# Will this change to a Trainium2 kernel pass its check?

The kernel runs 3 model parts in a row (unet, mamba780, pythia1b) on the 8 cores of one Trainium2 chip. It is written with Tile and Bass and kept as a source tree under src/, which a build step joins into one file. The check builds it, runs it in the instruction-level simulator with the race detector on, and compares the outputs with a reference. The source before the change passes.

## The change

~~~diff
--- a/src/common/arena.py
+++ b/src/common/arena.py
@@ -1,7 +1,7 @@
 from contextlib import contextmanager
 from src.common.kernel import BF, F32, P
 BASE, END = 16512, 229344
-SIZES = dict(CONST=8192, UW=33280, UG=23040, UA=19968, MO=9216, PK=49152, MA=27648, MW=28928, YT=7680, SPARE=5600)
+SIZES = dict(CONST=8192, UW=33280, UG=23040, UA=19968, MO=9216, PK=49152, MA=27648, MW=29568, YT=7680, SPARE=4960)
 START, _at = {}, BASE
 for _name, _size in SIZES.items():
     START[_name] = _at
--- /dev/null
+++ b/src/common/warm.py
@@ -0,0 +1,4 @@
+def warm(k, n, bank):
+    for _ in range(n):
+        k.pe.matmul(bank[:], k.sb["eye_bf"][:], k.sb["warm"][:])
+
--- a/src/mamba/config.py
+++ b/src/mamba/config.py
@@ -6,7 +6,7 @@
 CHUNKS = 10
 EXTRA = 4
 FOLD = ((0, 10, 128), (1, 11, 96), (8, 12, 16), (9, 13, 16))
-Z, U, BC, DT, WIDTH = 0, 384, 768, 1024, 1030
+Z, U, BC, DT, DT_END, WIDTH = 0, 384, 768, 1024, 1030, 1056
 EPS = 1e-5
 MASK = -(2.0**100)
 EIGHT = ("core_a", "core_b", "hbm")
--- a/src/mamba/prep.py
+++ b/src/mamba/prep.py
@@ -2,7 +2,7 @@
 from src.common.consts import repeat_table, second_table
 from src.common.kernel import ALU, BF
 from src.common.stream import RING, TURN, ring
-from src.mamba.config import FOLD, MASK
+from src.mamba.config import DT_END, FOLD, MASK
 from src.mamba.plan import L_BC, L_BCX, L_DT, L_DTX, L_U, L_UX, L_Z, L_ZX, vectors
 NVEC = 13
 def columns_begin(k):
@@ -56,11 +56,12 @@
     for i in (L_Z, L_ZX, L_U, L_UX, L_BC, L_BCX, L_DT, L_DTX):
         v.wait_ge(ring(k, i), TURN * (i // RING + 1))
     for ch in range(10):
-        v.tensor_scalar(s["win"][:, ch], s["win"][:, ch], s["gcol"][:, ch : ch + 1], None, ALU.mult).then_inc(k.sem("mp.w"), 1)
+        w = s["win"][:, ch, 0:DT_END]
+        v.tensor_scalar(w, w, s["gcol"][:, ch : ch + 1], None, ALU.mult).then_inc(k.sem("mp.w"), 1)
 def repeats(k):
     s, v = k.sb, k.dve
     v.wait_ge(k.sem("mp.w"), 10)
     for ch, x, rows in FOLD:
-        w = s["win"][0:rows, ch]
-        v.scalar_tensor_tensor(w, s["win"][0:rows, x], s["gcol"][0:rows, x : x + 1], w, ALU.mult, ALU.add).then_inc(k.sem("mp.w"), 1)
+        w = s["win"][0:rows, ch, 0:DT_END]
+        v.scalar_tensor_tensor(w, s["win"][0:rows, x, 0:DT_END], s["gcol"][0:rows, x : x + 1], w, ALU.mult, ALU.add).then_inc(k.sem("mp.w"), 1)
 
--- a/src/mamba/proj.py
+++ b/src/mamba/proj.py
@@ -1,5 +1,5 @@
 from src.common.exchange import arrival
-from src.mamba.config import CHUNKS, DT, MINE, WIDTH, Z
+from src.mamba.config import CHUNKS, DT, DT_END, MINE, Z
 from src.mamba.norm import GATHER
 def begin(k):
     for piece, value in (("A", 48), ("F", 96), ("B", 48)):
@@ -10,7 +10,7 @@
     s, pe = k.sb, k.pe
     for i in range(3):
         for ch in range(CHUNKS):
-            mm = pe.matmul(bank[:, 6 * i : 6 * i + 6], s["yT"][:, ch, 128 * i : 128 * i + 128], s["win"][:, ch, DT:WIDTH], start=(ch == 0), stop=(ch == 9))
+            mm = pe.matmul(bank[:, 6 * i : 6 * i + 6], s["yT"][:, ch, 128 * i : 128 * i + 128], s["win"][:, ch, DT:DT_END], start=(ch == 0), stop=(ch == 9))
     mm.then_inc(k.sem("mj.pe"), 1)
 def channels(k, bank, first):
     for ch in range(CHUNKS):
--- a/src/pythia/plan.py
+++ b/src/pythia/plan.py
@@ -8,7 +8,7 @@
 PLAN += pack("MA", 0, [("kp", (P, TOK, HEAD), BF)])
 PLAN += pack("UW", 0, [("wup", (P, CHUNKS, 128 * UP), BF)])
 PLAN += [("wdown", (P, UP, 2048), BF, "MW", 0), ("pwo", (P, 2, 2048), BF, "MW", 32768)]
-PLAN += pack("SPARE", 4352, [("prow", (NROWS, 128), BF), ("pcol", (P, NROWS), F32), ("rot", (64, 64), BF)])
+PLAN += pack("SPARE", 3712, [("prow", (NROWS, 128), BF), ("pcol", (P, NROWS), F32), ("rot", (64, 64), BF)])
 PLAN += pack("UA", 2560, [("xrow", (TOK, 128 * OWN), BF)])
 PLAN += pack("UA", 6400, [
     ("xh", (TOK, 128 * OWN), BF), ("xT", (P, CHUNKS, TOK), BF), ("ha", (P, CHUNKS, TOK), BF), ("hm", (P, CHUNKS, TOK), BF), ("pgain", (P, 4, CHUNKS, TOK), BF),
--- a/src/schedule.py
+++ b/src/schedule.py
@@ -1,6 +1,7 @@
 from src.common import arena, stream
 from src.common.exchange import PIECES, arrival, on_rank0_wait, sends_done
 from src.common.kernel import BF
+from src.common.warm import warm
 from src.common.tables import EXP, GELU, SILU, load_table
 from src.mamba import conv as m_conv, decay, gate, norm, output as m_output, plan as mamba, prep, proj, ssd
 from src.pythia import attention as p_attention, ffn, norm as p_norm, output as p_output, plan as pythia, prep as p_prep, qkv as p_qkv
@@ -17,24 +18,25 @@
     load.vectors(k)
     k.act.wait_ge(arrival(k, 0, "B"), 16)
     prep.dmas(k)
+    warm(k, 12, k.ps[7])
     conv.convolve1(k)
     after_gather(k, 0)
-    stream.issue(k, unet.L_C2, weights[unet.L_C2 : unet.EARLY])
-    stream.issue(k, pythia.L_KP, pythia.early(k))
+    stream.issue(k, unet.L_C2, weights[unet.L_C2 : unet.L_KS])
     conv.block2(k)
     prep.columns(k, k.ps[7])
     prep.diagonals(k)
     after_gather(k, 1)
-    stream.issue(k, unet.L_KS, weights[unet.EARLY :])
-    inputs = mamba.loads(k)
-    stream.issue(k, mamba.L_Z, inputs[0:2])
+    stream.issue(k, unet.L_KS, weights[unet.L_KS :])
+    stream.issue(k, pythia.L_KP, pythia.early(k))
+    warm(k, 12, k.ps[0])
     conv.convolve2(k)
     conv.block3(k)
     p_prep.dmas(k)
     after_gather(k, 2)
-    stream.issue(k, mamba.L_U, inputs[2:])
+    stream.issue(k, mamba.L_Z, mamba.loads(k))
     stream.issue(k, mamba.L_O, mamba.output_loads(k))
     stream.issue(k, pythia.L_K, pythia.resident(k, "k"))
+    warm(k, 14, k.ps[7])
     attention.run(k)
     conv.send(k, 3, "gB", 256)
     prep.gains(k)
@@ -42,66 +44,61 @@
     k.pe.wait_ge(k.sem("un.h"), 8)
     p_prep.columns(k, k.ps[5])
     p_prep.keys(k, (k.ps[0], k.ps[1]))
-    after_gather(k, 3)
-    stream.issue(k, pythia.L_Q, pythia.resident(k, "q"))
     output.project(k)
+    warm(k, 16, k.ps[7])
 def mamba_layer(k, y0):
     b = k.ps
     after_gather(k, 4)
-    stream.issue(k, pythia.L_V, pythia.resident(k, "vp"))
+    stream.issue(k, pythia.L_Q, pythia.resident(k, "qvp"))
     stream.issue(k, pythia.L_UP0, pythia.up(k, 0))
     stream.issue(k, pythia.L_UP1, pythia.up(k, 1))
     k.pe.wait_ge(k.sem("pk.ac"), 6)
     output.turn_rows(k)
     norm.squares(k)
     proj.begin(k)
-    got = output.send_rows(k, y0)
     proj.dt(k, b[0])
+    norm.sums(k, b[7])
     proj.channels(k, b[3], 384)
-    norm.sums(k, b[7])
-    for x in range(2):
-        proj.channels(k, b[1 + x], 768 + 128 * x)
+    proj.channels(k, b[1], 768)
+    decay.steps(k, b[0])
+    decay.cumulate(k, b[0])
+    decay.fades(k, 0, b[7])
+    proj.channels(k, b[2], 896)
+    decay.fades(k, 1, b[0])
     norm.spread(k, b[6])
-    decay.steps(k, b[0])
     m_conv.pad(k)
-    m_conv.scale(k, 2)
-    decay.cumulate(k, b[0])
-    for x in range(2):
+    for x in (2, 0, 1):
         m_conv.scale(k, x)
-    for m in (1, 2):
-        proj.channels(k, b[3 + m], 384 + 128 * m)
-    decay.fades(k, 0, b[7])
+    proj.channels(k, b[4], 512)
+    decay.fades(k, 2, b[7])
+    proj.channels(k, b[5], 640)
+    decay.fades(k, 3, b[0])
+    for x in (3, 4):
+        m_conv.scale(k, x)
+    m_conv.taps(k, 0)
+    decay.fades(k, 4, b[7])
+    m_conv.taps(k, 1)
     proj.gate(k, b[6], 2, "mn.dv", 2)
     gate.copy_z(k, 2, b[6])
-    for x in (3, 4):
-        m_conv.scale(k, x)
-    decay.fades(k, 1, b[0])
-    m_conv.taps(k, 0)
-    m_conv.taps(k, 1)
-    proj.gate(k, b[6], 1, "mg.z", 1)
-    decay.fades(k, 2, b[7])
-    gate.copy_z(k, 1, b[6])
-    m_conv.taps(k, 2)
-    decay.fades(k, 3, b[0])
-    proj.gate(k, b[6], 0, "mg.z", 2)
-    gate.copy_z(k, 0, b[6])
-    decay.fades(k, 4, b[7])
-    m_conv.taps(k, 3)
-    m_conv.taps(k, 4)
+    got = output.send_rows(k, y0)
+    for x in (2, 3, 4):
+        m_conv.taps(k, x)
     load_table(k, SILU)
     for x in range(5):
         m_conv.activate(k, x)
+    ssd.link(k, b[7])
+    proj.gate(k, b[6], 1, "mg.z", 1)
+    gate.copy_z(k, 1, b[6])
+    ssd.turn(k)
+    ssd.values(k)
     k.pe.wait_ge(k.sem("mf.ac"), 16)
     m_output.residual24(k, b[0])
-    k.pe.wait_ge(k.sem("mg.z"), 3)
-    m_output.residual(k, b[6])
+    proj.gate(k, b[6], 0, "mg.z", 2)
+    gate.copy_z(k, 0, b[6])
+    m_output.residual(k, b[3])
     k.sp.wait_ge(k.sem("mo.xp"), 1)
     k.sp.wait_ge(k.sem("mj.pe"), 9)
-    weights = pythia.last(k)
-    stream.issue(k, pythia.L_PO, weights[0:2])
-    ssd.link(k, b[7])
-    ssd.turn(k)
-    ssd.values(k)
+    stream.issue(k, pythia.L_PO, pythia.last(k)[0:2])
     gate.silu(k, 2)
     ssd.states(k, b[7], b[0])
     for c in (1, 0):
--- a/src/unet/load.py
+++ b/src/unet/load.py
@@ -34,6 +34,7 @@
     v.memset(s["ones_bf"][:], 1.0)
     v.memset(s["inv64"][:], 1.0 / 64)
     v.memset(s["neghalf"][:], -0.5)
+    v.memset(s["warm"][:], 0.0)
     v.memset(s["vec"][:, ZERO, :], 0.0)
     for g in ("gA", "gB"):
         v.memset(s[g][:, :, COL - 1 : COL], 0.0)
--- a/src/unet/plan.py
+++ b/src/unet/plan.py
@@ -48,12 +48,13 @@
     ("rec0", (P, 512), F32, "UA", 14944),
     ("rec1", (P, 128), F32, "UA", 16992),
     ("inv64", (P, 128), BF, "CONST", 3072),
+    ("warm", (P, 512), BF, "MA", 26400),
     ("neghalf", (P, 128), F32, "CONST", 3456),
     ("pt", (P, 2, 4, 512), BF, "UG", 0),
     ("ptc", (P, 4, 512), BF, "MA", 12288),
     ("yT", (P, CHUNKS, 384), BF, "YT", 0),
 ]
-L_C1, L_C2, L_Q, L_QS, L_K, EARLY, L_KS, L_V, L_VS, L_O = 0, 3, 6, 7, 8, 9, 10, 11, 12, 13
+L_C1, L_C2, L_Q, L_QS, L_K, L_KS, L_V, L_VS, L_O, EARLY = 0, 3, 6, 7, 8, 9, 10, 11, 12, 13
 LOADS = 14
 def _rows(dst, src):
     by = src.rearrange("(r q) n -> r q n", q=160)
~~~

## Review

The diff changes WIDTH in src/mamba/config.py from 1030 to 1056 and enlarges MW by 640 bytes while SPARE shrinks by as much. Which lines of src/ use WIDTH, DT_END, the MW and SPARE regions, the tile win, and the new tile warm?

~~~text
$ grep -rnE 'WIDTH|DT_END|"MW"|"SPARE"|"win"|\bwarm\b|"MA"|EARLY|SIZES|START' src
src/mamba/proj.py:2:from src.mamba.config import CHUNKS, DT, MINE, WIDTH, Z
src/mamba/proj.py:13:            mm = pe.matmul(bank[:, 6 * i : 6 * i + 6], s["yT"][:, ch, 128 * i : 128 * i + 128], s["win"][:, ch, DT:WIDTH], start=(ch == 0), stop=(ch == 9))
src/mamba/proj.py:17:        mm = k.pe.matmul(bank[:, 0:384], k.sb["win"][:, ch, first : first + 128], k.sb["yT"][:, ch], start=(ch == 0), stop=(ch == 9))
src/mamba/proj.py:22:        mm = k.pe.matmul(bank[:, 0:384], k.sb["yT"][:, ch, 128 * i : 128 * i + 128], k.sb["win"][:, ch, Z : Z + MINE], start=(ch == 0), stop=(ch == 9))
src/mamba/config.py:9:Z, U, BC, DT, WIDTH = 0, 384, 768, 1024, 1030
src/mamba/plan.py:4:from src.mamba.config import BC, CHUNKS, DT, EXTRA, MINE, OUT, OUT_A, OUT_B, U, WIDTH, Z
src/mamba/plan.py:8:PLAN += pack("MW", 0, [("win", (P, KC, WIDTH), BF)])
src/mamba/plan.py:19:PLAN += pack("MA", 0, [("sq", (P, CHUNKS, 384), BF)])
src/mamba/plan.py:20:PLAN += pack("MA", 0, [("sz", (P, 3, MINE), BF), ("mg", (P, 3, MINE), BF), ("gT", (P, 3, 384), BF), ("sqj", (P, MINE), BF)])
src/mamba/plan.py:21:PLAN += pack("MA", 7680, [("Rb", (P, 384), F32), ("uS", (P, 5, 392), BF), ("valT", (P, 3, 384), BF), ("putT", (P, 384), BF), ("getT", (P, 384), BF)])
src/mamba/plan.py:22:PLAN += pack("MA", 16992, [
src/mamba/plan.py:38:    win, w = k.sb["win"], {x: k.ins[f"mamba780_w_{x}"] for x in ("z", "u", "dt")}
src/mamba/prep.py:59:        v.tensor_scalar(s["win"][:, ch], s["win"][:, ch], s["gcol"][:, ch : ch + 1], None, ALU.mult).then_inc(k.sem("mp.w"), 1)
src/mamba/prep.py:64:        w = s["win"][0:rows, ch]
src/mamba/prep.py:65:        v.scalar_tensor_tensor(w, s["win"][0:rows, x], s["gcol"][0:rows, x : x + 1], w, ALU.mult, ALU.add).then_inc(k.sem("mp.w"), 1)
src/pythia/plan.py:4:from src.unet.plan import EARLY
src/pythia/plan.py:8:PLAN += pack("MA", 0, [("kp", (P, TOK, HEAD), BF)])
src/pythia/plan.py:10:PLAN += [("wdown", (P, UP, 2048), BF, "MW", 0), ("pwo", (P, 2, 2048), BF, "MW", 32768)]
src/pythia/plan.py:11:PLAN += pack("SPARE", 4352, [("prow", (NROWS, 128), BF), ("pcol", (P, NROWS), F32), ("rot", (64, 64), BF)])
src/pythia/plan.py:18:PLAN += pack("MA", 7680, [("rv", (P, 8, 2 * TOK), F32), ("y2row", (TOK, 2048), BF), ("po", (P, CHUNKS, TOK), F32), ("ysl", (P, 2, TOK), F32),
src/pythia/plan.py:20:L_KP = EARLY
src/schedule.py:22:    stream.issue(k, unet.L_C2, weights[unet.L_C2 : unet.EARLY])
src/schedule.py:28:    stream.issue(k, unet.L_KS, weights[unet.EARLY :])
src/common/arena.py:4:SIZES = dict(CONST=8192, UW=33280, UG=23040, UA=19968, MO=9216, PK=49152, MA=27648, MW=28928, YT=7680, SPARE=5600)
src/common/arena.py:5:START, _at = {}, BASE
src/common/arena.py:6:for _name, _size in SIZES.items():
src/common/arena.py:7:    START[_name] = _at
src/common/arena.py:18:    assert byte <= SIZES[region], (region, name, byte)
src/common/arena.py:22:        k.sb[name] = k.nc.alloc_sbuf_tensor_at(name, list(shape), dtype, offset=START[region] + byte)
src/unet/plan.py:53:    ("ptc", (P, 4, 512), BF, "MA", 12288),
src/unet/plan.py:56:L_C1, L_C2, L_Q, L_QS, L_K, EARLY, L_KS, L_V, L_VS, L_O = 0, 3, 6, 7, 8, 9, 10, 11, 12, 13
~~~

The grep showed win at MW byte 0 and tiles in MA in src/mamba/plan.py, src/pythia/plan.py and src/unet/plan.py, while wdown and pwo lie at MW bytes 0 and 32768. Which tiles of src/mamba/plan.py and which DMA loads share those regions?

~~~text
$ cat -n src/mamba/plan.py | sed -n '1,75p'
1	from concourse import bass
2	from src.common.arena import pack
3	from src.common.kernel import BF, F32, P
4	from src.mamba.config import BC, CHUNKS, DT, EXTRA, MINE, OUT, OUT_A, OUT_B, U, WIDTH, Z
5	from src.unet.plan import LOADS as UNET_LOADS
6	KC = CHUNKS + EXTRA
7	PLAN = pack("CONST", 4096, [("tri", (P, 128), F32), ("ones_f", (P, 128), F32), ("mask4", (P, 512), BF), ("mask_f", (P, 512), F32)])
8	PLAN += pack("MW", 0, [("win", (P, KC, WIDTH), BF)])
9	PLAN += pack("CONST", 1632, [("tri_bf", (P, 128), BF), ("dah", (P, 18), BF), ("dal", (P, 18), BF), ("gT24", (P, 3, 24), BF)])
10	PLAN += pack("MO", 0, [("wom", (P, 24, OUT), BF)])
11	PLAN += pack("UG", 0, [("G", (P, 24, 384), BF)])
12	PLAN += pack("UA", 6400, [
13	    ("E", (P, 18, 128), BF), ("vald", (P, 3, MINE), BF), ("vald2", (P, 2, MINE), BF), ("S1", (P, MINE), BF), ("S2", (P, MINE), BF),
14	    ("ysum", (P, 2, MINE), F32)])
15	PLAN += pack("UA", 19456, [("wcol", (P, 10), BF), ("sel", (P, 4, OUT_B), BF)])
16	PLAN += pack("UG", 18432, [
17	    ("link", (P, 384), BF), ("put2", (P, 2, 128), BF), ("y1a", (P, 3, OUT_A), BF), ("y1b", (P, 3, OUT_B), BF), ("xb", (P, 3, OUT_B), BF),
18	    ("G24", (P, 24, 24), BF), ("ssg24", (24, 8), F32), ("y24", (24, OUT), BF), ("x24", (24, OUT), BF)])
19	PLAN += pack("MA", 0, [("sq", (P, CHUNKS, 384), BF)])
20	PLAN += pack("MA", 0, [("sz", (P, 3, MINE), BF), ("mg", (P, 3, MINE), BF), ("gT", (P, 3, 384), BF), ("sqj", (P, MINE), BF)])
21	PLAN += pack("MA", 7680, [("Rb", (P, 384), F32), ("uS", (P, 5, 392), BF), ("valT", (P, 3, 384), BF), ("putT", (P, 384), BF), ("getT", (P, 384), BF)])
22	PLAN += pack("MA", 16992, [
23	    ("dg", (P, 20, 128), BF), ("dskip", (P, 3, 128), BF), ("mvrow", (17, 128), BF), ("trow", (4, 640), BF), ("brow3", (1, 18), BF),
24	    ("gcol", (P, 17), F32), ("tapc", (P, 20), F32), ("b18", (P, 18), F32), ("skc", (P, 3), F32), ("rst", (P, 3), F32),
25	    ("dx", (P, 18), F32), ("dl", (P, 18), F32), ("dt", (P, 18), F32), ("da", (P, 18), F32), ("na", (P, 6), F32), ("nrl", (P, 18), F32),
26	    ("tot", (P, 18), F32), ("er", (P, 18), F32), ("de", (P, 18), F32), ("et", (P, 18), F32), ("ssq", (P, 3), F32),
27	    ("ssg", (P, 8, 3), F32), ("rs", (P, 3), F32), ("rs24", (24, 1), F32), ("selx", (P, 4, OUT_B), F32)])
28	FIRST = UNET_LOADS
29	L_Z, L_ZX, L_U, L_UX, L_BC, L_BCX, L_DT, L_DTX, L_O = range(FIRST, FIRST + 9)
30	LOADS = FIRST + 9
31	def _rows(dst, src):
32	    by = src.rearrange("(r q) n -> r q n", q=160)
33	    return [(dst[:, 0:8], src.rearrange("(r q) n -> q r n", q=160)[0:128])] + [(dst[:, 8 + h], by[:, 128 + h : 160 : 2]) for h in range(2)]
34	def _extra(dst, src):
35	    last = src[1408:1440].rearrange("(c h) n -> c h n", h=2)
36	    return [(dst[:, 10], src[1280:1408]), (dst[0:96, 11], src[1440:1536]), (dst[0:16, 12:14], last)]
37	def loads(k):
38	    win, w = k.sb["win"], {x: k.ins[f"mamba780_w_{x}"] for x in ("z", "u", "dt")}
39	    mine = w["u"][:, bass.ds(k.rank(k.sp) * MINE, MINE)]
40	    out = []
41	    for at, n, src in ((Z, MINE, w["z"]), (U, MINE, mine), (BC, 256, w["u"][:, 3072:3328]), (DT, 6, w["dt"])):
42	        out += [_rows(win[:, :, at : at + n], src[0:1280]), _extra(win[:, :, at : at + n], src)]
43	    return out
44	def output_loads(k):
45	    w, rank = k.sb["wom"], k.rank(k.sp)
46	    by = k.ins["mamba780_w_o"].rearrange("(k p) n -> p k n", p=128)
47	    a, b = by[:, :, bass.ds(rank * OUT_A, OUT_A)], by[:, :, bass.ds(rank * OUT_B + 1280, OUT_B)]
48	    return [[(w[:, 0:12, 0:OUT_A], a[:, 0:12]), (w[:, 12:24, 0:OUT_A], a[:, 12:24]), (w[:, :, OUT_A:OUT], b)]]
49	def vectors(k):
50	    s, ins = k.sb, {x: k.ins[f"mamba780_{x}"] for x in ("g_a", "taps", "dt_bias", "a_log", "skip", "g_o")}
51	    g, r = ins["g_a"], s["mvrow"]
52	    by = g[0:1280].rearrange("(r q) -> r q", q=160)
53	    out = [(r[0:8, :], by[:, 0:128], False)]
54	    out += [(r[8 + h : 9 + h, :].rearrange("o (r c) -> o r c", r=8), by[:, 128 + h : 160 : 2].unsqueeze(0), True) for h in range(2)]
55	    out += [(r[10:11, :], g[1280:1408].unsqueeze(0), False), (r[11:12, 0:96], g[1440:1536].unsqueeze(0), False)]
56	    out += [(r[12 + h : 13 + h, 0:16], g[1408 + h : 1440 : 2].unsqueeze(0), True) for h in range(2)]
57	    out += [(r[14:17, :], ins["g_o"].rearrange("(m p) -> m p", p=128), False)]
58	    mine = ins["taps"][:, bass.ds(k.rank(k.act) * MINE, MINE)]
59	    out += [(s["trow"][:, 0:384], mine, False), (s["trow"][:, 384:640], ins["taps"][:, 3072:3328], False)]
60	    return out + [(s["brow3"][:, 6 * i : 6 * i + 6], ins[x].unsqueeze(0), False) for i, x in enumerate(("dt_bias", "a_log", "skip"))]
~~~

In src/mamba/plan.py lines 22-27 place twenty-five tiles from MA byte 16992 up, ending in selx, close to the new warm tile at byte 26400 for 1024 bytes. How does pack align, does arena.py check overlaps, and where does selx end?

~~~text
$ cat -n src/common/arena.py | sed -n '1,40p'
1	from contextlib import contextmanager
2	from src.common.kernel import BF, F32, P
3	BASE, END = 16512, 229344
4	SIZES = dict(CONST=8192, UW=33280, UG=23040, UA=19968, MO=9216, PK=49152, MA=27648, MW=28928, YT=7680, SPARE=5600)
5	START, _at = {}, BASE
6	for _name, _size in SIZES.items():
7	    START[_name] = _at
8	    _at += _size
9	assert _at <= END, _at
10	def pack(region, byte, tensors):
11	    rows = []
12	    for name, shape, dtype in tensors:
13	        size = 2 if dtype == BF else 4
14	        for n in shape[1:]:
15	            size *= n
16	        rows.append((name, shape, dtype, region, byte))
17	        byte += (size + 31) // 32 * 32
18	    assert byte <= SIZES[region], (region, name, byte)
19	    return rows
20	def place(k, plan):
21	    for name, shape, dtype, region, byte in plan:
22	        k.sb[name] = k.nc.alloc_sbuf_tensor_at(name, list(shape), dtype, offset=START[region] + byte)
23	def banks(k):
24	    for i in range(8):
25	        k.ps[i] = k.nc.alloc_psum_tensor(f"bank{i}", [P, 512], F32)
26	@contextmanager
27	def section(k, name, dram=()):
28	    k.sb.touched, k.ps.touched, done = frozenset(), frozenset(), {}
29	    with k.tc.tile_critical(name=name, done=done):
30	        yield
31	        fins = {k.sem(f"{name}.{e}"): eng for e, eng in (("pe", k.pe), ("act", k.act), ("dve", k.dve), ("pool", k.pool), ("sp", k.sp))}
32	        tiles = [t[:] for t in (*(k.sb[n] for n in sorted(k.sb.touched)), *(k.ps[i] for i in sorted(k.ps.touched)), *dram)]
33	        for fin, eng in fins.items():
34	            eng.nop().then_inc(fin, 1)
35	            done[(fin, 1)] = tiles
~~~

The listing of src/mamba/plan.py names selx, sel, OUT_A and OUT_B. What are the values, which engine writes selx and reads it, and which lines touch the neighbours rs24 and ssg, and eye_bf?

~~~text
$ grep -rnE 'selx|OUT_B\b.*=|OUT_A.*=|\bsel\b|^TOK|^HEAD|^UP\b|TOK.*= |eye_bf|ssg"\]|rs24' src
src/mamba/config.py:2:HEADS, HEAD = 6, 64
src/mamba/config.py:4:OUT_A, OUT_B = 160, 32
src/mamba/output.py:11:            mm = pe.matmul(bank[:, OUT_B * c : OUT_B * c + OUT_B], s["yT"][:, ch, 128 * c : 128 * c + 128], s["sel"][:, i], start=(i == 0), stop=(i == 3))
src/mamba/output.py:16:    s, pe, b, eye = k.sb, k.pe, bank[:].bitcast(BF), k.sb["eye_bf"]
src/mamba/output.py:20:        mm = pe.matmul(bank[0:24, 128 : 128 + OUT_B], s["yT"][:, ch, 360:384], s["sel"][:, i], start=(i == 0), stop=(i == 3))
src/mamba/output.py:41:    scale(k, s["rs24"][:], s["ssg24"][:], k.sem("mo.dv24"), 3, k.sem("mo.pool24"))
src/mamba/output.py:44:    v.scalar_tensor_tensor(s["y24"][:], bank[0:24, 0:OUT], s["rs24"][:], s["x24"][:], ALU.mult, ALU.add).then_inc(k.sem("mo.dv24"), 1)
src/mamba/output.py:53:    scale(k, k.sb["rs"][:, c : c + 1], k.sb["ssg"][:, :, c], k.sem("mo.dv"), 6 - 2 * c, k.sem("mo.pool"))
src/mamba/decay.py:49:    pe.matmul(bank[:, 0 : 128 * n], s["eye_bf"][:], s["mask4"][:, 0 : 128 * n], start=True, stop=False)
src/mamba/gate.py:30:        mm = pe.transpose(b[:, 128 * m : 128 * m + 128], s["mg"][:, c, 128 * m : 128 * m + 128], s["eye_bf"][:])
src/mamba/gate.py:51:    p.remote_dma_broadcast_einops(s["ssg"][:], s["ssq"][:], repeat="R p i -> S p R i", **how)
src/mamba/plan.py:15:PLAN += pack("UA", 19456, [("wcol", (P, 10), BF), ("sel", (P, 4, OUT_B), BF)])
src/mamba/plan.py:27:    ("ssg", (P, 8, 3), F32), ("rs", (P, 3), F32), ("rs24", (24, 1), F32), ("selx", (P, 4, OUT_B), F32)])
src/mamba/ssd.py:23:    b4, b5, eye = k.ps[4][:].bitcast(BF), k.ps[5][:].bitcast(BF), s["eye_bf"]
src/mamba/prep.py:22:    k.act.dma_start(out=k.sb["selx"][:].rearrange("p i n -> p (i n)"), in_=mine).then_inc(ld, 16)
src/mamba/prep.py:25:    eye, b = s["eye_bf"], bank[:].bitcast(BF)
src/mamba/prep.py:45:    v.tensor_copy(s["sel"][:], s["selx"][:]).then_inc(dv, 1)
src/mamba/prep.py:50:        v.tensor_scalar(s["dg"][:, i], s["eye_bf"][:], s["tapc"][:, i : i + 1], None, ALU.mult)
src/mamba/prep.py:52:        mm = v.tensor_scalar(s["dskip"][:, m], s["eye_bf"][:], s["skc"][:, m : m + 1], None, ALU.mult)
src/pythia/norm.py:21:        mm = k.pe.transpose(bank[:].bitcast(BF)[:, TOK * ch : TOK * ch + TOK], k.sb[src][:, 128 * ch : 128 * ch + 128], k.sb["eye_bf"][0:TOK, 0:TOK])
src/pythia/config.py:1:TOK, CH, PAST, HEAD, FF = 24, 2048, 128, 256, 8192
src/pythia/config.py:4:UP = FF // 8 // 128
src/pythia/attention.py:13:            mm = pe.matmul(bank_t[:, b : b + 1], s["kT"][:, m, b], qk[:, 0, m, b : b + 1], start=(b + m == 0), stop=(b == TOK - 1 and m == 1), skip_group_check=True)
src/pythia/attention.py:19:        pe.matmul(bank[0:TOK, PAST : PAST + 1], s["prod"][:, m], s["ones_f"][:, 0:1], start=(m == 0), stop=(m == 1))
src/pythia/attention.py:37:    pe.transpose(bank_p[:].bitcast(BF)[:, 0:TOK], s["pe1"][:, 0:PAST], s["eye_bf"][0:TOK, 0:TOK]).then_inc(ap, 1)
src/pythia/ffn.py:12:            mm = pe.matmul(bank[:, TOK * j : TOK * j + TOK], s["wup"][:, ch, 128 * j : 128 * j + 128], s["hm"][:, ch], start=(ch == 0), stop=(ch == 15))
src/pythia/qkv.py:13:            mm = pe.matmul(bank[:, TOK * m : TOK * m + TOK], s[w][:, ch, 128 * m : 128 * m + 128], s["ha"][:, ch], start=(ch == 0), stop=(ch == 15))
src/pythia/prep.py:19:    pe.transpose(b[:, 0:NROWS], s["prow"][:], s["eye_bf"][0:NROWS, 0:NROWS]).then_inc(k.sem("pp.pe"), 1)
src/pythia/prep.py:37:            mm = pe.transpose(bank[:, 128 * i : 128 * i + 128], s["kp"][:, b0 + i, 128 * m : 128 * m + 128], s["eye_bf"][:])
src/unet/output.py:33:    bank, eye = k.ps[0][:].bitcast(BF), s["eye_bf"]
src/unet/plan.py:8:    ("eye_bf", (P, 128), BF, "CONST", 2560),
src/unet/attention.py:32:        mm = k.pe.matmul(bank[base : base + 64, 128 * i : 128 * i + 128], lhs, k.sb["eye_bf"][:], tile_position=(0, base))
src/unet/load.py:42:    v.tensor_copy(s["eye_bf"][:], s["eye"][:]).then_inc(dv, 1)
src/unet/load.py:45:    wide, fold, cols, eye = k.ps[0][:].bitcast(BF), k.ps[1][:].bitcast(BF), k.ps[2][:].bitcast(BF), s["eye_bf"]
src/unet/load.py:62:    cols, eye = k.ps[2][:].bitcast(BF), s["eye_bf"]
~~~

pack rounds each tile up to 32 bytes and asserts region size but no overlap; from byte 16992 the rounded sizes of plan.py lines 23-27 reach 25920 before selx, whose 4*32*4 = 512 bytes end at 26432, past warm's start 26400. When does prep.py line 22 load selx, and when is it read?

~~~text
$ cat -n src/mamba/prep.py | sed -n '1,67p'
1	from concourse import bass
2	from src.common.consts import repeat_table, second_table
3	from src.common.kernel import ALU, BF
4	from src.common.stream import RING, TURN, ring
5	from src.mamba.config import FOLD, MASK
6	from src.mamba.plan import L_BC, L_BCX, L_DT, L_DTX, L_U, L_UX, L_Z, L_ZX, vectors
7	NVEC = 13
8	def columns_begin(k):
9	    k.dve.memset(k.sb["prow"][:], 0.0)
10	    k.dve.memset(k.sb["mvrow"][:], 0.0).then_inc(k.sem("mp.dv"), 1)
11	def dmas(k):
12	    ld = k.sem("mp.ld")
13	    table = k.nc.inline_tensor(second_table(MASK), name="second_table")
14	    pick = k.nc.inline_tensor(repeat_table().reshape(8 * 128, 128), name="repeat_table")
15	    k.act.wait_ge(k.sem("mp.dv"), 1)
16	    for dst, src, slow in vectors(k):
17	        k.act.dma_start(out=dst, in_=src, allow_slow_non_contiguous=slow).then_inc(ld, 16)
18	    k.act.dma_start(out=k.sb["tri"][:], in_=table[:, 0:128]).then_inc(ld, 16)
19	    k.act.dma_start(out=k.sb["ones_f"][:], in_=table[:, 128:256]).then_inc(ld, 16)
20	    k.act.dma_start(out=k.sb["mask_f"][:], in_=table[:, 256:768]).then_inc(ld, 16)
21	    mine = pick[bass.ds(k.rank(k.act) * 128, 128), :]
22	    k.act.dma_start(out=k.sb["selx"][:].rearrange("p i n -> p (i n)"), in_=mine).then_inc(ld, 16)
23	def columns(k, bank):
24	    s, pe, v, tp, dv = k.sb, k.pe, k.dve, k.sem("mp.pe"), k.sem("mp.dv")
25	    eye, b = s["eye_bf"], bank[:].bitcast(BF)
26	    pe.wait_ge(k.sem("mp.ld"), 16 * (NVEC + 4))
27	    pe.transpose(b[:, 0:17], s["mvrow"][:], eye[0:17, 0:17])
28	    for m in range(5):
29	        pe.transpose(b[:, 32 + 4 * m : 36 + 4 * m], s["trow"][:, 128 * m : 128 * m + 128], eye[0:4, 0:4])
30	    pe.matmul(bank[:, 64:82], s["ones_bf"][0:1, :], s["brow3"][:]).then_inc(tp, 1)
31	    v.memset(s["wcol"][:], 1.0)
32	    v.wait_ge(tp, 1)
33	    v.tensor_copy(s["mask4"][:], s["mask_f"][:]).then_inc(dv, 1)
34	    v.tensor_copy(s["gcol"][:], b[:, 0:17]).then_inc(dv, 1)
35	    v.tensor_copy(s["tapc"][:], b[:, 32:52]).then_inc(dv, 1)
36	    v.tensor_copy(s["b18"][:], bank[:, 64:82]).then_inc(dv, 1)
37	    v.wait_ge(dv, 5)
38	    v.tensor_copy(s["skc"][0:64, :], s["b18"][0:64, 12:18:2])
39	    v.tensor_copy(s["skc"][64:128, :], s["b18"][64:128, 13:18:2]).then_inc(dv, 1)
40	    v.wait_ge(dv, 6)
41	    v.memset(s["wcol"][:, 0:1], 2.0)
42	    v.memset(s["wcol"][0:96, 1:2], 2.0)
43	    v.memset(s["wcol"][0:16, 8:10], 2.0)
44	    v.tensor_copy(s["tri_bf"][:], s["tri"][:])
45	    v.tensor_copy(s["sel"][:], s["selx"][:]).then_inc(dv, 1)
46	def diagonals(k):
47	    s, v = k.sb, k.dve
48	    v.wait_ge(k.sem("mp.dv"), 7)
49	    for i in range(20):
50	        v.tensor_scalar(s["dg"][:, i], s["eye_bf"][:], s["tapc"][:, i : i + 1], None, ALU.mult)
51	    for m in range(3):
52	        mm = v.tensor_scalar(s["dskip"][:, m], s["eye_bf"][:], s["skc"][:, m : m + 1], None, ALU.mult)
53	    mm.then_inc(k.sem("mp.dv"), 1)
54	def gains(k):
55	    s, v = k.sb, k.dve
56	    for i in (L_Z, L_ZX, L_U, L_UX, L_BC, L_BCX, L_DT, L_DTX):
57	        v.wait_ge(ring(k, i), TURN * (i // RING + 1))
58	    for ch in range(10):
59	        v.tensor_scalar(s["win"][:, ch], s["win"][:, ch], s["gcol"][:, ch : ch + 1], None, ALU.mult).then_inc(k.sem("mp.w"), 1)
60	def repeats(k):
61	    s, v = k.sb, k.dve
62	    v.wait_ge(k.sem("mp.w"), 10)
63	    for ch, x, rows in FOLD:
64	        w = s["win"][0:rows, ch]
65	        v.scalar_tensor_tensor(w, s["win"][0:rows, x], s["gcol"][0:rows, x : x + 1], w, ALU.mult, ALU.add).then_inc(k.sem("mp.w"), 1)
~~~

The diff calls prep.dmas just before the first warm, and memsets warm in src/unet/load.py ahead of the lines that copy eye_bf. Which engine stands where there, which semaphores does the vector engine raise after the memset, and what does the tensor engine wait for?

~~~text
$ cat -n src/unet/load.py | sed -n '1,75p'
1	from concourse import bass
2	from src.common.kernel import ALU, BF
3	from src.common.tables import SILU, load_table
4	from src.common.consts import first_table
5	from src.unet.config import COL, POS, S1, TIME, VECTORS, ZERO
6	NV = len(VECTORS)
7	def dmas(k):
8	    s, ins, ld, lv = k.sb, k.ins, k.sem("in.x"), k.sem("in.v")
9	    table = k.nc.inline_tensor(first_table(), name="first_table")
10	    k.act.dma_start(out=s["eye"][:], in_=table[:, 0:128]).then_inc(ld, 16)
11	    k.pool.remote_dma_hostgen_rebase()
12	    k.sp.dma_start(out=s["xt"][:], in_=ins["unet_x"].rearrange("(i p) c -> p i c", p=128)).then_inc(ld, 16)
13	    k.sp.dma_start(out=s["groups_f"][:], in_=table[:, 128:640]).then_inc(k.sem("in.g"), 16)
14	    for i, name in enumerate(VECTORS):
15	        row = ins[f"unet_{name}"]
16	        row = row if name == "time" else row.unsqueeze(0)
17	        k.act.dma_start(out=s["vrow"][i : i + 1, :], in_=row).then_inc(k.sem("in.v1") if i < 2 else lv, 16)
18	    load_table(k, SILU)
19	    odd = k.rank(k.act) % 2
20	    for i, x in enumerate("qk"):
21	        row = ins[f"unet_b_{x}"].unsqueeze(0)
22	        k.act.dma_start(out=s["brow"][2 * i : 2 * i + 1, :], in_=row[:, bass.ds(odd * 192, 128)]).then_inc(lv, 16)
23	        for half in (0, 64):
24	            k.act.dma_start(out=s["brow"][2 * i + 1 : 2 * i + 2, half : half + 64], in_=row[:, 128:192]).then_inc(lv, 16)
25	    row = ins["unet_b_v"].unsqueeze(0)
26	    k.act.dma_start(out=s["brv"][:, 0:128], in_=row[:, bass.ds(odd * 192, 128)]).then_inc(lv, 16)
27	    k.act.dma_start(out=s["brv"][:, 128:160], in_=row[:, bass.ds(odd * 32 + 128, 32)]).then_inc(lv, 16)
28	def four(k, n):
29	    src = k.sb["vrow"][0:n, 128:160].unsqueeze(1).to_broadcast([n, 4, 32])
30	    return k.dve.tensor_copy(k.sb["vrow4"][0:n].rearrange("p (j c) -> p j c", j=4), src)
31	def turn(k):
32	    s, v, pe = k.sb, k.dve, k.pe
33	    ld, dv, tp = k.sem("in.x"), k.sem("in.dv"), k.sem("in.pe")
34	    v.memset(s["ones_bf"][:], 1.0)
35	    v.memset(s["inv64"][:], 1.0 / 64)
36	    v.memset(s["neghalf"][:], -0.5)
37	    v.memset(s["vec"][:, ZERO, :], 0.0)
38	    for g in ("gA", "gB"):
39	        v.memset(s[g][:, :, COL - 1 : COL], 0.0)
40	        v.memset(s[g][:, :, COL + POS : COL + POS + 1], 0.0)
41	    v.wait_ge(ld, 32)
42	    v.tensor_copy(s["eye_bf"][:], s["eye"][:]).then_inc(dv, 1)
43	    v.wait_ge(k.sem("in.v1"), 32)
44	    four(k, 2).then_inc(dv, 1)
45	    wide, fold, cols, eye = k.ps[0][:].bitcast(BF), k.ps[1][:].bitcast(BF), k.ps[2][:].bitcast(BF), s["eye_bf"]
46	    pe.wait_ge(dv, 1)
47	    for i in range(4):
48	        pe.transpose(wide[:, 128 * i : 128 * i + 128], s["xt"][:, i, 0:128], eye[:])
49	    for i in range(4):
50	        mm = pe.transpose(fold[32 * i : 32 * i + 32, 0:128], s["xt"][:, i, 128:160], eye[:], tile_position=(0, 32 * i))
51	    mm.then_inc(tp, 1)
52	    pe.wait_ge(dv, 2)
53	    pe.transpose(cols[:, 0:2], s["vrow"][0:2, 0:128], eye[0:2, 0:2])
54	    pe.transpose(cols[:, 16:18], s["vrow4"][0:2], eye[0:2, 0:2]).then_inc(tp, 1)
55	    v.wait_ge(tp, 2)
56	    for tile in range(2):
57	        v.tensor_copy(s["vec"][:, 0:2, tile], cols[:, 16 * tile : 16 * tile + 2]).then_inc(dv, 1)
58	    v.wait_ge(k.sem("in.g"), 16)
59	    v.tensor_copy(s["groups"][:], s["groups_f"][:]).then_inc(dv, 1)
60	def vectors(k):
61	    s, v, pe, dv, tp = k.sb, k.dve, k.pe, k.sem("in.dv"), k.sem("in.pe")
62	    cols, eye = k.ps[2][:].bitcast(BF), s["eye_bf"]
63	    v.wait_ge(k.sem("in.v"), 16 * (NV - 2 + 8))
64	    four(k, NV).then_inc(dv, 1)
65	    pe.wait_ge(dv, 6)
66	    pe.transpose(cols[:, 0:NV], s["vrow"][0:NV, 0:128], eye[0:NV, 0:NV])
67	    pe.transpose(cols[:, 16 : 16 + NV], s["vrow4"][0:NV], eye[0:NV, 0:NV])
68	    pe.transpose(cols[:, 32:36], s["brow"][:], eye[0:4, 0:4])
69	    pe.matmul(k.ps[3][:, 0:160], s["ones_bf"][0:1, :], s["brv"][:]).then_inc(tp, 1)
70	    v.wait_ge(tp, 3)
71	    for tile in range(2):
72	        v.tensor_copy(s["vec"][:, 2:NV, tile], cols[:, 16 * tile + 2 : 16 * tile + NV]).then_inc(dv, 1)
73	    v.tensor_copy(s["bcol"][:], cols[:, 32:36])
74	    v.tensor_copy(s["bvb"][:], k.ps[3][:, 0:160]).then_inc(dv, 1)
75	    v.wait_ge(dv, 9)
~~~

The diff shows only hunks of src/schedule.py, and the order on each engine around prep.dmas, warm and after_gather decides whether the accesses to warm and selx are ordered. What stands on the tensor engine and the ACT queue between the loads and the first warm?

~~~text
$ cat -n src/schedule.py | sed -n '1,60p'
1	from src.common import arena, stream
2	from src.common.exchange import PIECES, arrival, on_rank0_wait, sends_done
3	from src.common.kernel import BF
4	from src.common.tables import EXP, GELU, SILU, load_table
5	from src.mamba import conv as m_conv, decay, gate, norm, output as m_output, plan as mamba, prep, proj, ssd
6	from src.pythia import attention as p_attention, ffn, norm as p_norm, output as p_output, plan as pythia, prep as p_prep, qkv as p_qkv
7	from src.unet import attention, conv, load, output, plan as unet
8	def after_gather(k, n):
9	    k.sp.wait_ge(arrival(k, n, "B"), 16 * (n // 2 + 1))
10	def unet_layer(k):
11	    load.dmas(k)
12	    weights = unet.loads(k)
13	    stream.issue(k, 0, weights[0 : unet.L_C2])
14	    load.turn(k)
15	    prep.columns_begin(k)
16	    conv.block1(k)
17	    load.vectors(k)
18	    k.act.wait_ge(arrival(k, 0, "B"), 16)
19	    prep.dmas(k)
20	    conv.convolve1(k)
21	    after_gather(k, 0)
22	    stream.issue(k, unet.L_C2, weights[unet.L_C2 : unet.EARLY])
23	    stream.issue(k, pythia.L_KP, pythia.early(k))
24	    conv.block2(k)
25	    prep.columns(k, k.ps[7])
26	    prep.diagonals(k)
27	    after_gather(k, 1)
28	    stream.issue(k, unet.L_KS, weights[unet.EARLY :])
29	    inputs = mamba.loads(k)
30	    stream.issue(k, mamba.L_Z, inputs[0:2])
31	    conv.convolve2(k)
32	    conv.block3(k)
33	    p_prep.dmas(k)
34	    after_gather(k, 2)
35	    stream.issue(k, mamba.L_U, inputs[2:])
36	    stream.issue(k, mamba.L_O, mamba.output_loads(k))
37	    stream.issue(k, pythia.L_K, pythia.resident(k, "k"))
38	    attention.run(k)
39	    conv.send(k, 3, "gB", 256)
40	    prep.gains(k)
41	    prep.repeats(k)
42	    k.pe.wait_ge(k.sem("un.h"), 8)
43	    p_prep.columns(k, k.ps[5])
44	    p_prep.keys(k, (k.ps[0], k.ps[1]))
45	    after_gather(k, 3)
46	    stream.issue(k, pythia.L_Q, pythia.resident(k, "q"))
47	    output.project(k)
48	def mamba_layer(k, y0):
49	    b = k.ps
50	    after_gather(k, 4)
51	    stream.issue(k, pythia.L_V, pythia.resident(k, "vp"))
52	    stream.issue(k, pythia.L_UP0, pythia.up(k, 0))
53	    stream.issue(k, pythia.L_UP1, pythia.up(k, 1))
54	    k.pe.wait_ge(k.sem("pk.ac"), 6)
55	    output.turn_rows(k)
56	    norm.squares(k)
57	    proj.begin(k)
58	    got = output.send_rows(k, y0)
59	    proj.dt(k, b[0])
60	    proj.channels(k, b[3], 384)
~~~

selx is loaded by prep.py line 22 on the ACT queue, after ACT's waits for gather 0 (schedule.py line 18) and mp.dv (prep.py line 15); load.py puts warm's memset before that increment, and no wait in schedule.py lines 18-20 stands between the first warm and that load. How do the docs report a race?

~~~text
$ grep -rnE '[Rr]ace.detect|detect_race|data race|[Uu]ninitialized|another tensor|other tensor|[Oo]verlap.*(alloc|tensor)|stale' docs
(library or docs, not printed)
~~~

Beside the overlap, warm writes ps[7] and ps[0] and passes neither start nor stop to matmul, from the diff. Which lines of src/unet use banks 7 and 0, or mp.ld?

~~~text
$ grep -rnE 'ps\[|banks?\b.*=.*\bps\b|mp\.ld|b\[7\]' src/unet
src/unet/output.py:10:            mm = pe.matmul(k.ps[2][:, a:b], s["wo"][:, ch, 0:128], g[:, ch, COL + a : COL + b], start=(first and ch == 0), stop=(last and ch == 7), skip_group_check=True)
src/unet/output.py:22:            mm = pe.matmul(k.ps[3][32 * j : 32 * j + 32, 0:128], s["wo"][:, ch, 128:160], g[:, ch, at : at + 128],
src/unet/output.py:26:    v.scalar_tensor_tensor(s["x0"][:], k.ps[2][:], vec[:, BO, 0:1], s["xn0"][:], ALU.add, ALU.add).then_inc(y, 1)
src/unet/output.py:28:    v.scalar_tensor_tensor(s["x1"][:], k.ps[3][:, 0:128], vec[:, BO, 1:2], s["xn1"][:], ALU.add, ALU.add).then_inc(y, 1)
src/unet/output.py:33:    bank, eye = k.ps[0][:].bitcast(BF), s["eye_bf"]
src/unet/conv.py:44:    wide, fold = k.ps[0][:].bitcast(BF)[:, 0:512], k.ps[1][:].bitcast(BF)[:, 0:128]
src/unet/conv.py:55:    convolve(k, 0, k.sb["wc1"], L_C1, k.sb["gA"], k.ps[4], k.ps[5])
src/unet/conv.py:58:    wide, fold = k.ps[4][:], k.ps[5][:, 0:128]
src/unet/conv.py:67:    convolve(k, 1, k.sb["wc2"], L_C2, k.sb["gB"], k.ps[2], k.ps[3])
src/unet/conv.py:71:    for a, (out, bank, x) in enumerate((("xn0", k.ps[2][:], "x0"), ("xn1", k.ps[3][:, 0:128], "x1"))):
src/unet/attention.py:9:    lo, hi = (k.ps[b] for b in RING[t % 2])
src/unet/attention.py:28:        v.tensor_reduce(k.sb["negm"][:, head, col : col + 1], k.ps[bank][:], AXIS.X, ALU.max, negate=True).then_inc(k.sem("un.mx"), 1)
src/unet/attention.py:55:        mm = scores_t(k, k.ps[b], slice(0, 512), 64 * i, s["k0"][:, r], s["q0"][:], s["mrow"][:])
src/unet/attention.py:59:        a.copy(s["mrowc"][:], k.ps[6][:, 0:256]).then_inc(ex, 1)
src/unet/attention.py:62:        a.activation(s["pt"][:, i, rt], k.ps[b][:], ACT.Exp).then_inc(ex, 1)
src/unet/attention.py:69:            bank, cols = k.ps[TURNED[pair][half]], slice(256 * rt, 256 * rt + 256)
src/unet/attention.py:74:        src = k.ps[TURNED[pair][half]][:].rearrange("p (r t) -> p r t", r=2)
src/unet/attention.py:83:            mm = k.pe.matmul(k.ps[bank][64 * head : 64 * head + 64, :], val, k.sb["pt"][:, head, rt], start=(rt == 0), stop=(rt == 3),
src/unet/attention.py:92:                mm = k.pe.matmul(k.ps[bank][32 * j : 32 * j + 32, 0:128], val, k.sb["ptc"][:, rt, 128 * j : 128 * j + 128],
src/unet/attention.py:97:    rec, mixed, sums, h = (("rec0", k.ps[0][:], k.ps[1][:], "h0"), ("rec1", k.ps[6][:, 0:128], k.ps[7][:, 0:128], "h1"))[i]
src/unet/attention.py:124:    minus_max(k, k.ps[0], ((0, 0, range(4)), (64, 1, range(4))), 8)
src/unet/attention.py:126:    k.act.copy(k.sb["mrow"][:], k.ps[0][:]).then_inc(k.sem("un.ex"), 1)
src/unet/attention.py:133:    minus_max(k, k.ps[6], ((0, 2, (0, 1)), (64, 2, (2, 3))), 12)
src/unet/load.py:45:    wide, fold, cols, eye = k.ps[0][:].bitcast(BF), k.ps[1][:].bitcast(BF), k.ps[2][:].bitcast(BF), s["eye_bf"]
src/unet/load.py:62:    cols, eye = k.ps[2][:].bitcast(BF), s["eye_bf"]
src/unet/load.py:69:    pe.matmul(k.ps[3][:, 0:160], s["ones_bf"][0:1, :], s["brv"][:]).then_inc(tp, 1)
src/unet/load.py:74:    v.tensor_copy(s["bvb"][:], k.ps[3][:, 0:160]).then_inc(dv, 1)
src/unet/qkv.py:10:    pe, w, g, bank = k.pe, k.sb["wq"], k.sb["gA"], k.ps[0]
src/unet/qkv.py:25:        mm = k.pe.matmul(k.ps[1][:], k.sb["wk"][:, ch, 0:128], k.sb["gA"][:, ch, COL : COL + 512], start=(ch == 0), stop=(ch == 9))
src/unet/qkv.py:32:            mm = k.pe.matmul(k.ps[3][64 * half : 64 * half + 64, 0:256], k.sb["wq"][:, ch, 128:192], k.sb["gA"][:, ch, at : at + 256],
src/unet/qkv.py:39:            mm = k.pe.matmul(k.ps[2][half : half + 64, :], k.sb["wk"][:, ch, 128:192], k.sb["gA"][:, ch, COL : COL + 512],
src/unet/qkv.py:46:        out = k.ps[4 + t // 3][:, 160 * (t % 3) : 160 * (t % 3) + 160]
src/unet/qkv.py:55:    a.activation(s["q0"][:], k.ps[0][:], ACT.Identity, bias=s["bcol"][:, 0:1], scale=0.125).then_inc(qa, 1)
src/unet/qkv.py:57:    a.activation(s["ks"][:], k.ps[2][:], ACT.Identity, bias=s["bcol"][:, 3:4]).then_inc(qa, 1)
src/unet/qkv.py:59:    v.tensor_scalar(s["k0"][:], k.ps[1][:], s["bcol"][:, 2:3], None, ALU.add).then_inc(qd, 1)
src/unet/qkv.py:61:    v.tensor_scalar(s["qs"][:], k.ps[3][:, 0:256], 0.125, s["bcol"][:, 1:2], ALU.mult, ALU.add).then_inc(qd, 1)
src/unet/qkv.py:66:    v.tensor_tensor(s["v0"][:, 0:3], k.ps[4][:, 0:480].rearrange("p (t c) -> p t c", t=3), bias, ALU.add)
src/unet/qkv.py:68:    v.tensor_tensor(s["v0"][:, 3], k.ps[5][:, 0:160], s["bvb"][:], ALU.add).then_inc(k.sem("un.qd"), 1)
~~~

docs/trainium-docs/memories/02-psum.md line 206 says the race detector judges PSUM by bank and quadrant, so warm's banks matter; the grep found no mp.ld in src/unet. Which waits does src/unet/conv.py put on the tensor engine and ACT in block1, and could they order warm with selx's load?

~~~text
$ cat -n src/unet/conv.py | sed -n '1,80p'
1	from src.common.exchange import PIECES, arrival, gather160
2	from src.common.groupnorm import DVE_STEPS, combine, moments
3	from src.common.kernel import ACT, ALU, BF
4	from src.common.stream import RING, TURN, ring
5	from src.unet.config import B1, B2, BA, CHUNKS, COL, CUT, G1, G2, GA, S1, S2, ZERO
6	from src.unet.plan import L_C1, L_C2
7	def convolve(k, c, w, first, g, wide, fold):
8	    pe, cv = k.pe, k.sem("un.cv")
9	    def taps(chunks, a, b, begin, end):
10	        for j in range(3):
11	            i = first + j
12	            pe.wait_ge(ring(k, i), TURN * (i // RING + 1))
13	            for ch in chunks:
14	                at = COL - 1 + j
15	                mm = pe.matmul(wide[:, a:b], w[:, ch, j, 0:128], g[:, ch, at + a : at + b], start=(begin and j + ch == 0),
16	                               stop=(end and j == 2 and ch == 7), skip_group_check=True)
17	        return mm
18	    pe.wait_ge(arrival(k, c, "A"), 16)
19	    taps(range(8), 0, 256, True, False)
20	    pe.wait_ge(arrival(k, c, "F"), 32)
21	    taps((8, 9), 0, 512, False, False)
22	    pe.wait_ge(arrival(k, c, "B"), 16)
23	    taps(range(8), 256, 512, False, True).then_inc(cv, 1)
24	    for j in range(3):
25	        for ch in range(CHUNKS):
26	            for q in range(4):
27	                at = COL - 1 + j + 128 * q
28	                mm = pe.matmul(fold[32 * q : 32 * q + 32, 0:128], w[:, ch, j, 128:160], g[:, ch, at : at + 128],
29	                               start=(j + ch == 0), stop=(j * CHUNKS + ch == 29), tile_position=(0, 32 * q))
30	    mm.then_inc(cv, 1)
31	def activate(k, n, src0, src1, func):
32	    s, a, h = k.sb, k.act, k.sem("un.h")
33	    if n:
34	        a.wait_ge(k.sem("agl"), PIECES * n)
35	    a.wait_ge(k.sem("gn.dv"), DVE_STEPS * n + 18)
36	    a.activation(s["h0"][:], src0, func, bias=s["gn_bi"][:, 0:1], scale=s["gn_sc"][:, 0:1]).then_inc(h, 1)
37	    a.wait_ge(k.sem("gn.dv"), DVE_STEPS * n + 19)
38	    a.activation(s["h1"][:], src1, func, bias=s["gn_bi"][:, 1:2], scale=s["gn_sc"][:, 1:2]).then_inc(h, 1)
39	def send(k, n, buf, cut):
40	    k.pool.wait_ge(k.sem("un.h"), 2 * n + 2)
41	    gather160(k, n, k.sb[buf], COL, k.sb["h0"][:], k.sb["h1"], cut)
42	def block1(k):
43	    s, vec, v, a = k.sb, k.sb["vec"], k.dve, k.act
44	    wide, fold = k.ps[0][:].bitcast(BF)[:, 0:512], k.ps[1][:].bitcast(BF)[:, 0:128]
45	    v.wait_ge(k.sem("in.dv"), 5)
46	    moments(k, 0, 0, wide, vec[:, ZERO])
47	    moments(k, 0, 1, fold, vec[:, ZERO])
48	    combine(k, 0, vec[:, G1], vec[:, B1], vec[:, ZERO])
49	    a.wait_ge(k.sem("gn.dv"), 7)
50	    a.copy(s["x0"][:], wide)
51	    a.copy(s["x1"][:], fold)
52	    activate(k, 0, wide, fold, ACT.Silu)
53	    send(k, 0, "gA", CUT)
54	def convolve1(k):
55	    convolve(k, 0, k.sb["wc1"], L_C1, k.sb["gA"], k.ps[4], k.ps[5])
56	def block2(k):
57	    vec, v, cv = k.sb["vec"], k.dve, k.sem("un.cv")
58	    wide, fold = k.ps[4][:], k.ps[5][:, 0:128]
59	    v.wait_ge(k.sem("in.dv"), 10)
60	    for a, src in enumerate((wide, fold)):
61	        v.wait_ge(cv, 1 + a)
62	        moments(k, 1, a, src, vec[:, S1])
63	    combine(k, 1, vec[:, G2], vec[:, B2], vec[:, S1])
64	    activate(k, 1, wide, fold, ACT.Silu)
65	    send(k, 1, "gB", CUT)
66	def convolve2(k):
67	    convolve(k, 1, k.sb["wc2"], L_C2, k.sb["gB"], k.ps[2], k.ps[3])
68	def block3(k):
69	    s, vec, v, cv, dv = k.sb, k.sb["vec"], k.dve, k.sem("un.cv"), k.sem("un.res")
70	    v.wait_ge(k.sem("un.h"), 2)
71	    for a, (out, bank, x) in enumerate((("xn0", k.ps[2][:], "x0"), ("xn1", k.ps[3][:, 0:128], "x1"))):
72	        v.wait_ge(cv, 3 + a)
73	        v.scalar_tensor_tensor(s[out][:], bank, vec[:, S2, a : a + 1], s[x][:], ALU.add, ALU.add).then_inc(dv, 1)
74	        v.wait_ge(dv, 1 + a)
75	        moments(k, 2, a, s[out][:], vec[:, ZERO])
76	    combine(k, 2, vec[:, GA], vec[:, BA], vec[:, ZERO])
77	    activate(k, 2, s["xn0"][:], s["xn1"][:], ACT.Identity)
78	    send(k, 2, "gA", 256)
~~~

Where do the libraries define the race detector's errors for SBUF, and what do they call a read that meets an unordered write?

~~~text
$ grep -rnE 'RaceCondition|class .*Race|PsumBankConflict|UninitializedRead|uninit.*read|clobber|foreign|owner.*tensor' lib/concourse
(library or docs, not printed)
~~~

conv.py lines 18-23 hold PE only on gather and weight-ring counts after the first warm, and lines 49-52 run on ACT ahead of the loads; neither orders warm with selx. race_detector.pyi has RaceCondition at 41. The diff renumbers loads and reorders stream.issue: does the ring in stream.py, named by prep.py line 4, stay consistent?

~~~text
$ cat -n src/common/stream.py | sed -n '1,50p'
1	RING = 8
2	TURN = 48
3	def ring(k, i):
4	    return k.sem(f"w{i % RING}")
5	def issue(k, first, loads):
6	    for i, parts in enumerate(loads, first):
7	        assert len(parts) == 3
8	        if i >= RING:
9	            k.sp.wait_ge(ring(k, i), TURN * (i // RING))
10	        for dst, src in parts:
11	            k.sp.dma_start(out=dst, in_=src).then_inc(ring(k, i), 16)
~~~

stream.py lines 8-11 make SP wait for the previous load of a ring slot before it issues the next, so that order waits only on DMA completions; the tensors' list order in src/unet/plan.py was not seen. The open risk is warm against selx.

## Verdict

1. The change adds warm at MA byte 26400 (1024 bytes), widens win, moves SPARE and reorders loads and projections.
2. win takes 14*1056*2 = 29568 bytes, exactly the new MW. SPARE starts 640 bytes later and prow's offset falls by 640, so its address stays.
3. MA: mamba/plan.py 22-27 start at 16992. With arena.py line 17 rounding to 32, dg to trow end at 24416, the tiles up to rs24 at 25920, and selx (4*32*4 = 512) at 26432. Thus warm shares its first 32 bytes with selx. Nothing in arena.py checks overlap.
4. Writer: prep.py line 22 loads selx by DMA on the ACT queue, after mp.dv. The memset of warm precedes mp.dv's increment on DVE, so that pair is ordered.
5. Reader: the first warm, twelve PE matmuls, follows prep.dmas. PE's first wait on mp.ld is likely prep.columns line 26, later in PE order; src/unet has no mp.ld. ACT's wait for gather 0 rests on block1, not on the matmuls. Neither direction is ordered: RaceCondition. This risk weighs most, and it likely fires.
6. The later warms read selx's bytes after mp.ld, but the race likely stops the run first.
7. Ring: stream.py line 9 waits only on DMA completions. The order of unet loads, the bank reuse by warm and the mamba reorder stay open, weighed lower.

Forecast: data race.

## The check

~~~text
tile_stack_unet_mamba780_pythia1b.py: 35 modules, 1701 lines
E   concourse.bass_interp.WorkerRaceCondition: Worker process crashed during simulation: 1 (exit code 1), 2 (exit code 1), 3 (exit code 1), 4 (exit code 1), 5 (exit code 1), 6 (exit code 1), 7 (exit code 1), 8 (exit code 1)
E   Worker 1 raised bass_rust.RaceCondition: Single-core race (core 0)
E   WRITE(timed_kernel/selx_207) without proper synchronization with prior op READ(timed_kernel/warm_140) which is PE instruction #34, but this WRITE is only synchronized with PE instructions through #18. The current op is SDMA packets on HWDGE queue of Activation (qActDynamicHW) engines 0,1,2,3,4,5,6,7,8,9,10,11,12,13,14,15 (#35 on engine 0).
E   Prior Instruction I-422 :  PE Matmult out=[dt.float32@bank7_set:[[512, 128], [1, 512]]] in=[dt.bfloat16@timed_kernel/warm_140_set:[[512, 128], [1, 512]], dt.bfloat16@timed_kernel/eye_bf_97_set:[[128, 128], [1, 128]]] start_tensor_calc=True stop_tensor_calc=True tile_size=(128, 128) tile_position=(0, 0)  layer=timed_kernel
E   Current Instruction I-410 : ACT DMACopy out=[dt.float32@timed_kernel/selx_207_set:[[128, 128], [1, 128]], R64[Activation_bcreg0_lo:Activation_bcreg0_hi]] in=[dt.float32@repeat_table_set:R[Activation_tmp_4724][[128, 128], [1, 128]], R64[Activation_bcreg0_lo:Activation_bcreg0_hi]] queue=qActDynamicHW mode=Copy oob_is_err=True cce_op=AluOpType.bypass single_packet=False ant_dge_precooked=True  update:S[mp_ld]+=16 layer=timed_kernel
E   Prior READ AP: PhysicalAccessPattern(ap=[[512, 128], [1, 512]], offset=0, dtype=dt.bfloat16, dynamic_ap_info=None, memref='timed_kernel/warm_140', memsetref='timed_kernel/warm_140_set', shape_register=None, bass_ap=None)
E   Current WRITE AP: PhysicalAccessPattern(ap=[[128, 128], [1, 128]], offset=0, dtype=dt.float32, dynamic_ap_info=None, memref='timed_kernel/selx_207', memsetref='timed_kernel/selx_207_set', shape_register=None, bass_ap=None)
E   Shadow view of prior READ:138
E   Shadow view of current WRITE:293
E   Prior Instruction Traceback:
E     File "test_sim_stack_unet_mamba780_pythia1b.py", line 1161, in test_tile_stack_unet_mamba780_pythia1b
E       _rtest()
E     File "test_sim_stack_unet_mamba780_pythia1b.py", line 867, in test_tile_stack_unet_mamba780_pythia1b
E       _ret = tile_stack_unet_mamba780_pythia1b_kernel(tc, ins, outs)
E     File "src/main.py:9, in tile_stack_unet_mamba780_pythia1b_kernel
E       schedule__run(common_kernel__Kernel(tc, ins, outs))
E     File "src/schedule.py:174, in schedule__run
E       schedule__unet_layer(k)
E     File "src/schedule.py:21, in schedule__unet_layer
E       common_warm__warm(k, 12, k.ps[7])
E     File "src/common/warm.py:3, in common_warm__warm
E       k.pe.matmul(bank[:], k.sb["eye_bf"][:], k.sb["warm"][:])
E   Current Instruction Traceback:
E     File "test_sim_stack_unet_mamba780_pythia1b.py", line 1161, in test_tile_stack_unet_mamba780_pythia1b
E       _rtest()
E     File "test_sim_stack_unet_mamba780_pythia1b.py", line 867, in test_tile_stack_unet_mamba780_pythia1b
E       _ret = tile_stack_unet_mamba780_pythia1b_kernel(tc, ins, outs)
E     File "src/main.py:9, in tile_stack_unet_mamba780_pythia1b_kernel
E       schedule__run(common_kernel__Kernel(tc, ins, outs))
E     File "src/schedule.py:174, in schedule__run
E       schedule__unet_layer(k)
E     File "src/schedule.py:20, in schedule__unet_layer
E       mamba_prep__dmas(k)
E     File "src/mamba/prep.py:22, in mamba_prep__dmas
E       k.act.dma_start(out=k.sb["selx"][:].rearrange("p i n -> p (i n)"), in_=mine).then_inc(ld, 16)
E   caused by RuntimeError: in instruction I-410: OpDebugInfo(OpDebugInfoData { op_name: None, tensorizer_id: None, filename: Some("tile_stack_unet_mamba780_pythia1b.py"), lineno: Some(604), bass_funcname: Some("mamba_prep__dmas"), kernel_name: Some("test_tile_stack_unet_mamba780_pythia1b:timed_kernel"), 
E   (The other workers' errors are in this exception's `raised`, and on stderr.)
1 failed
~~~

## Finding the cause

The output names selx's DMA write at prep.py line 22 against the read of warm by PE at warm.py line 3, with the write ordered only after PE's instructions up to 18. From the diff's hunk in src/pythia/plan.py, which of its tiles reach MA above byte 26432?

~~~text
$ cat -n src/pythia/plan.py | sed -n '1,60p'
1	from src.common.arena import pack
2	from src.common.kernel import BF, F32, P
3	from src.mamba.plan import LOADS as MAMBA_LOADS
4	from src.unet.plan import EARLY
5	from src.pythia.config import CHUNKS, HEAD, NROWS, OWN, TOK, UP
6	PLAN = pack("PK", 0, [("kT", (P, 2, TOK, 128), BF), ("pwq", (P, CHUNKS, HEAD), BF), ("pwk", (P, CHUNKS, HEAD), BF), ("pwv", (P, CHUNKS, HEAD), BF),
7	                      ("vp", (P, TOK, HEAD), BF)])
8	PLAN += pack("MA", 0, [("kp", (P, TOK, HEAD), BF)])
9	PLAN += pack("UW", 0, [("wup", (P, CHUNKS, 128 * UP), BF)])
10	PLAN += [("wdown", (P, UP, 2048), BF, "MW", 0), ("pwo", (P, 2, 2048), BF, "MW", 32768)]
11	PLAN += pack("SPARE", 3712, [("prow", (NROWS, 128), BF), ("pcol", (P, NROWS), F32), ("rot", (64, 64), BF)])
12	PLAN += pack("UA", 2560, [("xrow", (TOK, 128 * OWN), BF)])
13	PLAN += pack("UA", 6400, [
14	    ("xh", (TOK, 128 * OWN), BF), ("xT", (P, CHUNKS, TOK), BF), ("ha", (P, CHUNKS, TOK), BF), ("hm", (P, CHUNKS, TOK), BF), ("pgain", (P, 4, CHUNKS, TOK), BF),
15	    ("pt1", (P, CHUNKS, TOK), BF), ("qk", (P, 2, 2, TOK), BF), ("vT", (P, 2, TOK), F32), ("prod", (P, 2, TOK), F32), ("sS", (P, TOK), F32),
16	    ("pe1", (TOK, 130), BF), ("pT", (P, TOK), BF), ("dg2", (TOK, 2, TOK), F32), ("rp", (P, 2, TOK), F32), ("mixT", (P, 2, TOK), BF),
17	    ("upb", (P, UP, TOK), F32), ("hid", (P, UP, TOK), BF), ("eye8", (P, 128), BF)])
18	PLAN += pack("MA", 7680, [("rv", (P, 8, 2 * TOK), F32), ("y2row", (TOK, 2048), BF), ("po", (P, CHUNKS, TOK), F32), ("ysl", (P, 2, TOK), F32),
19	                          ("y2s", (TOK, HEAD), BF), ("lnst", (TOK, 24), F32), ("lnmv", (TOK, 2), F32), ("lnr", (TOK, 1), F32), ("smx", (TOK, 4), F32)])
20	L_KP = EARLY
21	L_K, L_Q, L_V, L_VP, L_UP0, L_UP1, L_PO, L_DN0, L_DN1 = range(MAMBA_LOADS, MAMBA_LOADS + 9)
22	def _thirds(dst, src, cuts):
23	    return [(dst[:, a:b], src[:, a:b]) for a, b in zip(cuts, cuts[1:])]
24	def _rows(x):
25	    return x.rearrange("(k p) n -> p k n", p=128)
26	def early(k):
27	    past = k.ins["pythia1b_k_past"].rearrange("b o s e -> s (b o) e")
28	    return [_thirds(k.sb["kp"], past, (0, 8, 16, 24))]
29	def resident(k, names):
30	    past = k.ins["pythia1b_v_past"].rearrange("b o s e -> s (b o) e")
31	    return [_thirds(k.sb["vp"], past, (0, 8, 16, 24)) if x == "p" else _thirds(k.sb[f"pw{x}"], _rows(k.ins[f"pythia1b_w_{x}"]), (0, 6, 11, 16)) for x in names]
32	def up(k, half):
33	    cuts = (0, 3, 6, 8) if half == 0 else (8, 11, 14, 16)
34	    return [_thirds(k.sb["wup"], _rows(k.ins["pythia1b_w_up"]), cuts)]
35	def last(k):
36	    o, dn = _rows(k.ins["pythia1b_w_o"]), _rows(k.ins["pythia1b_w_down"])
37	    w = k.sb["pwo"]
38	    out = [[(w[:, 0], o[:, 0]), (w[:, 1, 0:1024], o[:, 1, 0:1024]), (w[:, 1, 1024:2048], o[:, 1, 1024:2048])]]
39	    return out + [_thirds(k.sb["wdown"], dn, cuts) for cuts in ((0, 2, 3, 4), (4, 6, 7, 8))]
~~~

From the diff, warm is placed in src/unet/plan.py, and the loads are renumbered there. Which tiles does this plan hold beside warm, in which regions, and do any reach MA bytes from 26432 up?

~~~text
$ cat -n src/unet/plan.py | sed -n '1,80p'
1	from concourse import bass
2	from src.common.kernel import BF, F32, P
3	from src.unet.config import CHUNKS, MINE, PITCH
4	PLAN = [
5	    ("eye", (P, 128), F32, "CONST", 0),
6	    ("groups", (P, 512), BF, "CONST", 512),
7	    ("groups_f", (P, 512), F32, "UA", 14944),
8	    ("eye_bf", (P, 128), BF, "CONST", 2560),
9	    ("ones_bf", (P, 128), BF, "CONST", 2816),
10	    ("wc1", (P, CHUNKS, 3, MINE), BF, "UW", 0),
11	    ("wc2", (P, CHUNKS, 3, MINE), BF, "UW", 9600),
12	    ("wq", (P, CHUNKS, 192), BF, "UW", 19200),
13	    ("wk", (P, CHUNKS, 192), BF, "UW", 23040),
14	    ("wv", (P, CHUNKS, MINE), BF, "UW", 26880),
15	    ("wo", (P, CHUNKS, MINE), BF, "UW", 30080),
16	    ("gA", (P, CHUNKS, PITCH), BF, "UG", 0),
17	    ("gB", (P, CHUNKS, PITCH), BF, "UG", 11520),
18	    ("xt", (P, 4, MINE), BF, "UA", 0),
19	    ("x0", (P, 512), BF, "UA", 1280),
20	    ("x1", (P, 128), BF, "UA", 2304),
21	    ("xn0", (P, 512), F32, "UA", 2560),
22	    ("xn1", (P, 128), F32, "UA", 4608),
23	    ("h0", (P, 512), BF, "UA", 5120),
24	    ("h1", (P, 128), BF, "UA", 6144),
25	    ("vrow", (16, MINE), BF, "UA", 6400),
26	    ("vrow4", (16, 128), BF, "UA", 6720),
27	    ("vec", (P, 11, 2), F32, "UA", 6976),
28	    ("gn_st", (P, 12), F32, "UA", 7072),
29	    ("gn_mv", (P, 4), F32, "UA", 7136),
30	    ("gn_gm", (P, 4), F32, "UA", 7168),
31	    ("gn_hi", (P, 4), BF, "CONST", 1536),
32	    ("gn_lo", (P, 4), BF, "CONST", 1568),
33	    ("gn_ms", (P, 2), F32, "CONST", 1600),
34	    ("gn_sc", (P, 2), F32, "UA", 7200),
35	    ("gn_bi", (P, 2), F32, "UA", 7232),
36	    ("brow", (4, 128), BF, "UA", 7264),
37	    ("brv", (1, MINE), BF, "UA", 7520),
38	    ("bcol", (P, 4), F32, "UA", 7840),
39	    ("bvb", (P, MINE), F32, "UA", 7872),
40	    ("q0", (P, 512), BF, "UA", 8512),
41	    ("k0", (P, 512), BF, "UA", 9536),
42	    ("qs", (P, 256), BF, "UA", 10560),
43	    ("ks", (P, 512), BF, "UA", 11072),
44	    ("v0", (P, 4, MINE), BF, "UA", 12096),
45	    ("negm", (P, 3, 4), BF, "UA", 13376),
46	    ("mrow", (P, 512), BF, "UA", 13408),
47	    ("mrowc", (P, 256), BF, "UA", 14432),
48	    ("rec0", (P, 512), F32, "UA", 14944),
49	    ("rec1", (P, 128), F32, "UA", 16992),
50	    ("inv64", (P, 128), BF, "CONST", 3072),
51	    ("warm", (P, 512), BF, "MA", 26400),
52	    ("neghalf", (P, 128), F32, "CONST", 3456),
53	    ("pt", (P, 2, 4, 512), BF, "UG", 0),
54	    ("ptc", (P, 4, 512), BF, "MA", 12288),
55	    ("yT", (P, CHUNKS, 384), BF, "YT", 0),
56	]
57	L_C1, L_C2, L_Q, L_QS, L_K, L_KS, L_V, L_VS, L_O, EARLY = 0, 3, 6, 7, 8, 9, 10, 11, 12, 13
58	LOADS = 14
59	def _rows(dst, src):
60	    by = src.rearrange("(r q) n -> r q n", q=160)
61	    return [(dst[:, 0:8], src.rearrange("(r q) n -> q r n", q=160)[0:128])] + [(dst[:, 8 + h], by[:, 128 + h : 160 : 2]) for h in range(2)]
62	def loads(k):
63	    s, w = k.sb, {x: k.ins[f"unet_w_{x}"] for x in ("c1", "c2", "q", "k", "v", "o")}
64	    odd = k.rank(k.sp) % 2
65	    out = [_rows(s[f"w{c}"][:, :, j], w[c][j]) for c in ("c1", "c2") for j in range(3)]
66	    for x in "qk":
67	        out.append(_rows(s[f"w{x}"][:, :, 0:128], w[x][:, bass.ds(odd * 192, 128)]))
68	        out.append(_rows(s[f"w{x}"][:, :, 128:192], w[x][:, 128:192]))
69	    out.append(_rows(s["wv"][:, :, 0:128], w["v"][:, bass.ds(odd * 192, 128)]))
70	    out.append(_rows(s["wv"][:, :, 128:160], w["v"][:, bass.ds(odd * 32 + 128, 32)]))
71	    by = w["o"].rearrange("(k q) n -> q k n", q=320)
72	    last = w["o"].rearrange("(k q) n -> k q n", q=320)[:, 128:192].rearrange("k (x h) n -> k x (h n)", h=2)
73	    wo = s["wo"]
74	    out.append([(wo[:, 0:8:2], by[0:128]), (wo[:, 1:8:2], by[192:320]), (wo[:, 8:10].rearrange("p h n -> p (h n)"), last)])
75	    assert len(out) == LOADS - 1
76	    return out
~~~

In those two plans MA from 26432 up holds nothing but warm itself: ptc ends at 16384 and the pythia tiles in MA end below that, so 26432 fits warm up to 27456. From schedule.py, combine in block3 precedes the third warm on ps[7]: which lines make PE wait, and which banks does combine use?

~~~text
$ grep -rnE 'pe\.|ps\[|gn\.dv|gn\.pe|def |DVE_STEPS' src/common/groupnorm.py
2:DVE_STEPS = 19
4:def moments(k, n, a, src, shift):
5:    v, dv, at = k.dve, k.sem("gn.dv"), DVE_STEPS * n + 6 * a
20:    k.pe.wait_ge(dv, at + 6)
21:    bank = k.ps[6]
25:            mm = k.pe.matmul(bank[:, 2 * b : 2 * b + 2], block, term[:, two], start=(a + b == 0 and term is hi),
28:        mm.then_inc(k.sem("gn.pe"), 1)
29:def combine(k, n, gain, bias, shift):
30:    v, dv, at = k.dve, k.sem("gn.dv"), DVE_STEPS * n + 12
33:    v.wait_ge(k.sem("gn.pe"), n + 1)
34:    v.tensor_scalar(gm[:], k.ps[6][:, 0:4], 1.0 / SIZE, None, ALU.mult).then_inc(dv, 1)
~~~

groupnorm.py lines 20-28 make PE wait on gn.dv and use ps[6], so the group sums that precede combine hold PE after the vector engine's earlier work before the third warm; that bank is apart from ps[7]. This run asks whether moving warm past selx's end cures the race and whether another fault shows.

The race detector reports that the write of selx by the ACT queue's DMA (src/mamba/prep.py line 22) lacks order with the read of warm by PE instruction 34 (src/common/warm.py line 3, called at src/schedule.py line 21). src/unet/plan.py line 51, added by the change, puts warm at MA byte 26400 for 1024 bytes. src/mamba/plan.py lines 22-27, with pack rounding each tile to 32 bytes, put selx at 25920 for 512 bytes, so both own bytes 26400 to 26431. The DMA waits on mp.dv and gather 0, neither of which comes after the matmuls, and the first warm waits on no mp.ld. pack asserts only that a region is not exceeded, and warm is a lone row outside pack, so the build let it pass.

~~~diff
--- a/src/unet/plan.py
+++ b/src/unet/plan.py
@@ -48,7 +48,7 @@
     ("rec0", (P, 512), F32, "UA", 14944),
     ("rec1", (P, 128), F32, "UA", 16992),
     ("inv64", (P, 128), BF, "CONST", 3072),
-    ("warm", (P, 512), BF, "MA", 26400),
+    ("warm", (P, 512), BF, "MA", 26432),
     ("neghalf", (P, 128), F32, "CONST", 3456),
     ("pt", (P, 2, 4, 512), BF, "UG", 0),
     ("ptc", (P, 4, 512), BF, "MA", 12288),
~~~

The race between selx and warm should disappear, since warm then holds bytes 26432 to 27455, past selx's last byte and inside MA's 27648. The kernel likely passes; the reordered mamba layer and the bank reuse by the warm calls have been checked only in part.

~~~text
tile_stack_unet_mamba780_pythia1b.py: 35 modules, 1701 lines
E   concourse.bass_interp.WorkerRaceCondition: Worker process crashed during simulation: 1 (exit code 1), 2 (exit code 1), 3 (exit code 1), 4 (exit code 1), 5 (exit code 1), 6 (exit code 1), 7 (exit code 1), 8 (exit code 1)
E   Worker 1 raised bass_rust.PsumBankConflict: PSUM bank conflict (core 0): DVE READ(bank0) and the earlier PE WRITE(bank0) both use PSUM bank 0, partitions 0-31, and nothing orders them: the earlier instruction is PE instruction #1011 and engine DVE is only synchronized with PE instructions through #987. Two engines may not access one 2048-byte PSUM bank within the same 32-partition quadrant at the same time, reads included and whether or not their bytes overlap (here partitions 0-127 on PE and 0-23 on DVE): the bank is one single-ported RAM per partition and the hardware does not arbitrate. On trn2 the NEFF runs to completion and NRT reports TRAINIUM_NC_ERROR_TYPE_PSUM_COLLISION (NRT_EXEC_COMPLETED_WITH_ERR, code 1004), a colliding read can return corrupted data and a colliding Activation or DVE write is mostly dropped; measured for every pairing of a PE write, an Activation read or write and a DVE read or write in one block, clean across quadrants and across banks. Order the two with a semaphore wait, or put them on different banks. (neuron-cc's scheduler fences such pairs, in a 
E   Prior Instruction I-2310 :  PE Matmult out=[dt.float32@bank0_set:[[512, 128], [1, 384]]] in=[dt.bfloat16@timed_kernel/vald2_158_set+384:[[768, 128], [1, 384]], dt.bfloat16@timed_kernel/put2_165_set+128:[[256, 128], [1, 128]]] start_tensor_calc=True stop_tensor_calc=True tile_size=(128, 128) tile_position=(0, 0)  update:S[ms_pe]++1 layer=timed_kernel
E   Current Instruction I-2265 : DVE TensorCopy wait:S[mo_pe24]>=1 out=[dt.bfloat16@timed_kernel/x24_172_set:[[192, 24], [1, 160]]] in=[dt.bfloat16@bank0_set:[[1024, 24], [1, 160]]]  layer=timed_kernel
E   Prior WRITE AP: PhysicalAccessPattern(ap=[[512, 128], [1, 384]], offset=0, dtype=dt.float32, dynamic_ap_info=None, memref='bank0', memsetref='bank0_set', shape_register=None, bass_ap=None)
E   Current READ AP: PhysicalAccessPattern(ap=[[1024, 24], [1, 160]], offset=0, dtype=dt.bfloat16, dynamic_ap_info=None, memref='bank0', memsetref='bank0_set', shape_register=None, bass_ap=None)
E   Prior Instruction Traceback:
E     File "test_sim_stack_unet_mamba780_pythia1b.py", line 1161, in test_tile_stack_unet_mamba780_pythia1b
E       _rtest()
E     File "test_sim_stack_unet_mamba780_pythia1b.py", line 867, in test_tile_stack_unet_mamba780_pythia1b
E       _ret = tile_stack_unet_mamba780_pythia1b_kernel(tc, ins, outs)
E     File "src/main.py:9, in tile_stack_unet_mamba780_pythia1b_kernel
E       schedule__run(common_kernel__Kernel(tc, ins, outs))
E     File "src/schedule.py:176, in schedule__run
E       schedule__mamba_layer(k, y0)
E     File "src/schedule.py:103, in schedule__mamba_layer
E       mamba_ssd__states(k, b[7], b[0])
E     File "src/mamba/ssd.py:53, in mamba_ssd__states
E       pe.matmul(bank[:, 0:mamba_config__MINE], s["put2"][:, c], s["vald2"][:, c]).then_inc(sp, 1)
E   Current Instruction Traceback:
E     File "test_sim_stack_unet_mamba780_pythia1b.py", line 1161, in test_tile_stack_unet_mamba780_pythia1b
E       _rtest()
E     File "test_sim_stack_unet_mamba780_pythia1b.py", line 867, in test_tile_stack_unet_mamba780_pythia1b
E       _ret = tile_stack_unet_mamba780_pythia1b_kernel(tc, ins, outs)
E     File "src/main.py:9, in tile_stack_unet_mamba780_pythia1b_kernel
E       schedule__run(common_kernel__Kernel(tc, ins, outs))
E     File "src/schedule.py:176, in schedule__run
E       schedule__mamba_layer(k, y0)
E     File "src/schedule.py:95, in schedule__mamba_layer
E       mamba_output__residual24(k, b[0])
E     File "src/mamba/output.py:24, in mamba_output__residual24
E       v.tensor_copy(s["x24"][:, 0:mamba_config__OUT_A], b[0:24, 0:mamba_config__OUT_A])
E   (The other workers' errors are in this exception's `raised`, and on stderr.)
1 failed
~~~

The selx race is gone; the report now is PsumBankConflict on bank 0, where nothing orders the PE write of ssd.states at ssd.py line 53 with the DVE read of residual24 at output.py line 24. Which waits does src/mamba/ssd.py put before its matmuls, and on which DVE work do they rest?

~~~text
$ cat -n src/mamba/ssd.py | sed -n '1,80p'
1	from src.common.kernel import ALU, BF
2	from src.mamba.config import HEAD, HEADS, MINE
3	def heads(ap):
4	    return ap.rearrange("p (h e) -> p h e", h=HEADS)
5	def over(col, c, n):
6	    return col[:, HEADS * c : HEADS * c + HEADS].unsqueeze(2).to_broadcast([128, HEADS, n])
7	def link(k, bank):
8	    s, pe, a, v = k.sb, k.pe, k.act, k.dve
9	    pe.wait_ge(k.sem("mc.ac"), 2)
10	    for c in range(3):
11	        t = slice(128 * c, 128 * c + 128)
12	        mm = pe.matmul(bank[:, t], s["putT"][:, t], s["getT"][:, t])
13	    mm.then_inc(k.sem("ms.pe"), 1)
14	    a.wait_ge(k.sem("ms.pe"), 1)
15	    a.copy(s["link"][:], bank[:, 0:384]).then_inc(k.sem("ms.ac"), 1)
16	    v.wait_ge(k.sem("ms.ac"), 1)
17	    for c in range(3):
18	        v.wait_ge(k.sem("mf.ac"), 6 * c + 6)
19	        e = s["E"][:, 6 * c : 6 * c + 6]
20	        v.tensor_tensor(e, e, s["link"][:, 128 * c : 128 * c + 128].unsqueeze(1).to_broadcast([128, HEADS, 128]), ALU.mult).then_inc(k.sem("ms.dv"), 1)
21	def turn(k):
22	    s, pe, sp = k.sb, k.pe, k.sem("ms.pe")
23	    b4, b5, eye = k.ps[4][:].bitcast(BF), k.ps[5][:].bitcast(BF), s["eye_bf"]
24	    pe.wait_ge(k.sem("mc.ac"), 5)
25	    for c in range(3):
26	        for m in range(3):
27	            dst = (b4[:, 512 * c : 512 * c + 384] if c < 2 else b5[:, 0:384])[:, 128 * m : 128 * m + 128]
28	            mm = pe.transpose(dst, s["valT"][:, m, 128 * c : 128 * c + 128], eye[:])
29	        if c == 1:
30	            mm.then_inc(sp, 1)
31	    for c in range(2):
32	        mm = pe.transpose(b5[:, 512 + 128 * c : 640 + 128 * c], s["putT"][:, 128 * c : 128 * c + 128], eye[:])
33	    mm.then_inc(sp, 1)
34	def values(k):
35	    s, v, a, sp, dv = k.sb, k.dve, k.act, k.sem("ms.pe"), k.sem("ms.dv")
36	    b4, b5 = k.ps[4][:].bitcast(BF), k.ps[5][:].bitcast(BF)
37	    a.wait_ge(sp, 3)
38	    a.copy(s["put2"][:].rearrange("p c n -> p (c n)"), b5[:, 512:768]).then_inc(k.sem("ms.ac"), 1)
39	    v.wait_ge(sp, 2)
40	    for c in range(2):
41	        v.tensor_tensor(heads(s["vald"][:, c]), heads(b4[:, 512 * c : 512 * c + 384]), over(s["dt"], c, HEAD), ALU.mult).then_inc(dv, 1)
42	    v.wait_ge(k.sem("md.ac"), 7)
43	    for c in range(2):
44	        v.wait_ge(dv, 4 + c)
45	        v.tensor_tensor(heads(s["vald2"][:, c]), heads(s["vald"][:, c]), over(s["de"], c, HEAD), ALU.mult).then_inc(dv, 1)
46	    v.wait_ge(k.sem("ms.ac"), 2)
47	    v.tensor_tensor(heads(s["vald"][:, 2]), heads(b5[:, 0:384]), over(s["dt"], 2, HEAD), ALU.mult).then_inc(dv, 1)
48	def states(k, bank1, bank2):
49	    s, pe, v, sp, dv = k.sb, k.pe, k.dve, k.sem("ms.pe"), k.sem("ms.dv")
50	    pe.wait_ge(dv, 7)
51	    pe.wait_ge(k.sem("ms.ac"), 2)
52	    for c, bank in enumerate((bank1, bank2)):
53	        pe.matmul(bank[:, 0:MINE], s["put2"][:, c], s["vald2"][:, c]).then_inc(sp, 1)
54	    v.wait_ge(sp, 4)
55	    v.tensor_copy(s["S1"][:], bank1[:, 0:MINE]).then_inc(dv, 1)
56	    v.tensor_tensor(heads(s["Rb"][:]), heads(bank1[:, 0:MINE]), over(s["et"], 1, HEAD), ALU.mult).then_inc(dv, 1)
57	    v.wait_ge(sp, 5)
58	    v.wait_ge(dv, 10)
59	    v.tensor_tensor(s["S2"][:], s["Rb"][:], bank2[:, 0:MINE], ALU.add).then_inc(dv, 1)
60	def inside(k, c, bank):
61	    s, pe = k.sb, k.pe
62	    pe.wait_ge(k.sem("ms.dv"), 8)
63	    for m in range(3):
64	        pe.matmul(bank[:, 128 * m : 128 * m + 128], s["valT"][:, m, 128 * c : 128 * c + 128], s["dskip"][:, m], start=(m == 0), stop=False, skip_group_check=True)
65	    for h in range(HEADS):
66	        mm = pe.matmul(bank[:, HEAD * h : HEAD * h + HEAD], s["E"][:, 6 * c + h], s["vald"][:, c, HEAD * h : HEAD * h + HEAD],
67	                       start=False, stop=(h == HEADS - 1), skip_group_check=True)
68	    mm.then_inc(k.sem("ms.pe"), 1)
69	def carried_pe(k, c, bank):
70	    k.pe.wait_ge(k.sem("ms.dv"), 11)
71	    k.pe.matmul(bank[:, 0:MINE], k.sb["getT"][:, 128 * c : 128 * c + 128], k.sb["S2" if c == 2 else "S1"][:]).then_inc(k.sem("ms.pe"), 1)
72	def carried_dve(k, c, bank):
73	    k.dve.wait_ge(k.sem("ms.pe"), 11 - 2 * c)
74	    k.dve.tensor_tensor(heads(k.sb["ysum"][:, c - 1]), heads(bank[:, 0:MINE]), over(k.sb["er"], c, HEAD), ALU.mult).then_inc(k.sem("ms.dv"), 1)
75	def carried(k, c, bank):
76	    carried_pe(k, c, bank)
77	    carried_dve(k, c, bank)
~~~

The same report points to src/mamba/output.py line 24 and a wait on mo.pe24. Which engines do residual24 and residual use, in which banks, and which semaphores do they raise after their reads, so that the bank reuse could be ordered?

~~~text
$ cat -n src/mamba/output.py | sed -n '1,65p'
1	from src.common.exchange import to_rank0
2	from src.common.kernel import ALU, AXIS, BF
3	from src.common.stream import RING, TURN, ring
4	from src.mamba.config import EPS, INNER, OUT, OUT_A, OUT_B
5	from src.mamba.plan import L_O
6	PICK = (0, 1, 8, 9)
7	def residual(k, bank):
8	    s, pe = k.sb, k.pe
9	    for c in range(3):
10	        for i, ch in enumerate(PICK):
11	            mm = pe.matmul(bank[:, OUT_B * c : OUT_B * c + OUT_B], s["yT"][:, ch, 128 * c : 128 * c + 128], s["sel"][:, i], start=(i == 0), stop=(i == 3))
12	    mm.then_inc(k.sem("mo.xp"), 1)
13	    k.dve.wait_ge(k.sem("mo.xp"), 1)
14	    k.dve.tensor_copy(s["xb"][:].rearrange("p c n -> p (c n)"), bank[:, 0 : 3 * OUT_B]).then_inc(k.sem("mo.x"), 1)
15	def residual24(k, bank):
16	    s, pe, b, eye = k.sb, k.pe, bank[:].bitcast(BF), k.sb["eye_bf"]
17	    pe.transpose(b[0:24, 0:128], s["x0"][:, 360:384], eye[:])
18	    pe.transpose(b[0:24, 128:160], s["x1"][64:96, 104:128], eye[64:96, 64:96])
19	    for i, ch in enumerate(PICK):
20	        mm = pe.matmul(bank[0:24, 128 : 128 + OUT_B], s["yT"][:, ch, 360:384], s["sel"][:, i], start=(i == 0), stop=(i == 3))
21	    mm.then_inc(k.sem("mo.pe24"), 1)
22	    v = k.dve
23	    v.wait_ge(k.sem("mo.pe24"), 1)
24	    v.tensor_copy(s["x24"][:, 0:OUT_A], b[0:24, 0:OUT_A])
25	    v.tensor_copy(s["x24"][:, OUT_A:OUT], bank[0:24, 128 : 128 + OUT_B]).then_inc(k.sem("mo.dv24"), 1)
26	def scale(k, out, sums, dv, value, pool):
27	    v = k.dve
28	    v.tensor_reduce(out, sums, AXIS.X, ALU.add).then_inc(dv, 1)
29	    v.wait_ge(dv, value - 1)
30	    v.tensor_scalar(out, out, 1.0 / INNER, EPS, ALU.mult, ALU.add).then_inc(dv, 1)
31	    k.pool.wait_ge(dv, value)
32	    k.pool.tensor_tensor(out, out, k.sb["neghalf"][0 : out.shape[0], 0:1], ALU.pow).then_inc(pool, 1)
33	def last24(k, bank):
34	    s, pe, v = k.sb, k.pe, k.dve
35	    pe.wait_ge(ring(k, L_O), TURN * (L_O // RING + 1))
36	    pe.wait_ge(k.sem("mg.r24"), 32)
37	    for kk in range(24):
38	        mm = pe.matmul(bank[0:24, 0:OUT], s["G24"][:, kk], s["wom"][:, kk], start=(kk == 0), stop=(kk == 23))
39	    mm.then_inc(k.sem("mo.pe24"), 1)
40	    v.wait_ge(k.sem("mg.r24"), 32)
41	    scale(k, s["rs24"][:], s["ssg24"][:], k.sem("mo.dv24"), 3, k.sem("mo.pool24"))
42	    v.wait_ge(k.sem("mo.pool24"), 1)
43	    v.wait_ge(k.sem("mo.pe24"), 2)
44	    v.scalar_tensor_tensor(s["y24"][:], bank[0:24, 0:OUT], s["rs24"][:], s["x24"][:], ALU.mult, ALU.add).then_inc(k.sem("mo.dv24"), 1)
45	def hand_over(k):
46	    p, x, y = k.pool, k.sb["xrow"], k.sb["y24"]
47	    p.wait_ge(k.sem("mo.dv24"), 4)
48	    how = dict(remote_sem=k.sem("mo.r"), local_sem=k.sem("mg.l"), repeat="R p c -> S p (R c)")
49	    p.remote_dma_broadcast_einops(x[:, 0 : 8 * OUT_A], y[:, 0:OUT_A], **how)
50	    p.remote_dma_broadcast_einops(x[:, 8 * OUT_A :], y[:, OUT_A:OUT], **how)
51	def block_scale(k, c):
52	    k.dve.wait_ge(k.sem("mg.r"), 32)
53	    scale(k, k.sb["rs"][:, c : c + 1], k.sb["ssg"][:, :, c], k.sem("mo.dv"), 6 - 2 * c, k.sem("mo.pool"))
54	def project(k, c, bank):
55	    s, pe = k.sb, k.pe
56	    pe.wait_ge(k.sem("mg.r"), 32)
57	    for kk in range(24):
58	        mm = pe.matmul(bank[:, 0:OUT], s["G"][:, kk, 128 * c : 128 * c + 128], s["wom"][:, kk], start=(kk == 0), stop=(kk == 23))
59	    mm.then_inc(k.sem("mo.pe"), 1)
60	def evacuate(k, c, bank):
61	    s, v, n = k.sb, k.dve, 3 - c
62	    rs = s["rs"][:, c : c + 1]
63	    v.wait_ge(k.sem("mo.x"), 1)
64	    v.wait_ge(k.sem("mo.pool"), n)
65	    v.wait_ge(k.sem("mo.pe"), n)
~~~

The traceback puts the two calls at schedule.py lines 95 and 103 of the changed file. Which order does the changed mamba layer give to link, turn, values, gate, residual and states, and where is bank 6 next used?

~~~text
$ cat -n src/schedule.py | sed -n '46,124p'
46	    p_prep.keys(k, (k.ps[0], k.ps[1]))
47	    output.project(k)
48	    warm(k, 16, k.ps[7])
49	def mamba_layer(k, y0):
50	    b = k.ps
51	    after_gather(k, 4)
52	    stream.issue(k, pythia.L_Q, pythia.resident(k, "qvp"))
53	    stream.issue(k, pythia.L_UP0, pythia.up(k, 0))
54	    stream.issue(k, pythia.L_UP1, pythia.up(k, 1))
55	    k.pe.wait_ge(k.sem("pk.ac"), 6)
56	    output.turn_rows(k)
57	    norm.squares(k)
58	    proj.begin(k)
59	    proj.dt(k, b[0])
60	    norm.sums(k, b[7])
61	    proj.channels(k, b[3], 384)
62	    proj.channels(k, b[1], 768)
63	    decay.steps(k, b[0])
64	    decay.cumulate(k, b[0])
65	    decay.fades(k, 0, b[7])
66	    proj.channels(k, b[2], 896)
67	    decay.fades(k, 1, b[0])
68	    norm.spread(k, b[6])
69	    m_conv.pad(k)
70	    for x in (2, 0, 1):
71	        m_conv.scale(k, x)
72	    proj.channels(k, b[4], 512)
73	    decay.fades(k, 2, b[7])
74	    proj.channels(k, b[5], 640)
75	    decay.fades(k, 3, b[0])
76	    for x in (3, 4):
77	        m_conv.scale(k, x)
78	    m_conv.taps(k, 0)
79	    decay.fades(k, 4, b[7])
80	    m_conv.taps(k, 1)
81	    proj.gate(k, b[6], 2, "mn.dv", 2)
82	    gate.copy_z(k, 2, b[6])
83	    got = output.send_rows(k, y0)
84	    for x in (2, 3, 4):
85	        m_conv.taps(k, x)
86	    load_table(k, SILU)
87	    for x in range(5):
88	        m_conv.activate(k, x)
89	    ssd.link(k, b[7])
90	    proj.gate(k, b[6], 1, "mg.z", 1)
91	    gate.copy_z(k, 1, b[6])
92	    ssd.turn(k)
93	    ssd.values(k)
94	    k.pe.wait_ge(k.sem("mf.ac"), 16)
95	    m_output.residual24(k, b[0])
96	    proj.gate(k, b[6], 0, "mg.z", 2)
97	    gate.copy_z(k, 0, b[6])
98	    m_output.residual(k, b[3])
99	    k.sp.wait_ge(k.sem("mo.xp"), 1)
100	    k.sp.wait_ge(k.sem("mj.pe"), 9)
101	    stream.issue(k, pythia.L_PO, pythia.last(k)[0:2])
102	    gate.silu(k, 2)
103	    ssd.states(k, b[7], b[0])
104	    for c in (1, 0):
105	        gate.silu(k, c)
106	    ssd.inside(k, 2, b[4])
107	    ssd.carried(k, 2, b[7])
108	    gate.gate(k, 2, b[4])
109	    ssd.inside(k, 1, b[5])
110	    ssd.carried_pe(k, 1, b[0])
111	    ssd.inside(k, 0, b[3])
112	    gate.turn(k, 2, b[6])
113	    ssd.carried_dve(k, 1, b[0])
114	    on_rank0_wait(k, "un.rows", got)
115	    gate.send24(k)
116	    for c, bank, out in ((1, b[5], b[1]), (0, b[3], b[2])):
117	        gate.gate(k, c, bank)
118	        gate.turn(k, c, out)
119	    k.pe.wait_ge(k.sem("mg.out"), 1)
120	    m_output.last24(k, b[4])
121	    p_prep.gains(k)
122	    k.sp.wait_ge(k.sem("un.own"), 16)
123	    m_output.hand_over(k)
124	def pythia_layer(k, y1):
~~~

ssd.py line 50 waits for ms.dv 7, a count raised in values, which schedule.py now puts before residual24 on DVE, so it no longer covers output.py lines 24-25. The layer's gate calls also write b[6] after copy_z: which engines and waits does gate.py use for silu, copy_z, gate and turn?

~~~text
$ cat -n src/mamba/gate.py | sed -n '1,60p'
1	from src.common.kernel import ACT, ALU, BF
2	from src.mamba.config import MINE
3	def copy_z(k, c, bank):
4	    k.act.wait_ge(k.sem("mj.pe"), 9 - c)
5	    k.act.wait_ge(k.sem("mn.pool"), 1)
6	    k.act.activation(k.sb["sz"][:, c], bank[:, 0:MINE], ACT.Identity, scale=k.sb["rst"][:, c : c + 1]).then_inc(k.sem("mg.z"), 1)
7	def silu(k, c):
8	    k.act.wait_ge(k.sem("mg.z"), 3 - c)
9	    k.act.activation(k.sb["sz"][:, c], k.sb["sz"][:, c], ACT.Silu).then_inc(k.sem("mg.ac"), 1)
10	def gate(k, c, bank):
11	    s, v, a = k.sb, k.dve, k.act
12	    v.wait_ge(k.sem("ms.pe"), 10 - 2 * c)
13	    v.wait_ge(k.sem("mg.ac"), 3 - c)
14	    y = bank[:, 0:MINE]
15	    if c:
16	        v.wait_ge(k.sem("ms.dv"), 14 - c)
17	        v.tensor_tensor(s["ysum"][:, c - 1], y, s["ysum"][:, c - 1], ALU.add).then_inc(k.sem("mg.dv"), 1)
18	        v.wait_ge(k.sem("mg.dv"), 3 - c)
19	        y = s["ysum"][:, c - 1]
20	    v.tensor_tensor(s["mg"][:, c], y, s["sz"][:, c], ALU.mult).then_inc(k.sem("mg.out"), 1)
21	    a.wait_ge(k.sem("mg.out"), 3 - c)
22	    if c < 2:
23	        a.wait_ge(k.sem("mg.sq"), 2 - c)
24	    a.activation(s["sqj"][:], s["mg"][:, c], ACT.Square, accum_out=s["ssq"][:, c : c + 1]).then_inc(k.sem("mg.sq"), 1)
25	def turn(k, c, bank):
26	    s, pe, v, n = k.sb, k.pe, k.dve, 3 - c
27	    b = bank[:].bitcast(BF)
28	    pe.wait_ge(k.sem("mg.out"), n)
29	    for m in range(3):
30	        mm = pe.transpose(b[:, 128 * m : 128 * m + 128], s["mg"][:, c, 128 * m : 128 * m + 128], s["eye_bf"][:])
31	    mm.then_inc(k.sem("mg.pe"), 1)
32	    v.wait_ge(k.sem("mg.pe"), n)
33	    src = b[:, 0:384].rearrange("p (m t) -> p m t", m=3)
34	    gain = s["gcol"][:, 14:17].unsqueeze(2)
35	    if c == 2:
36	        v.tensor_tensor(s["gT24"][:], src[:, :, 104:128], gain.to_broadcast([128, 3, 24]), ALU.mult).then_inc(k.sem("mg.t"), 1)
37	    v.tensor_tensor(s["gT"][:, :, 128 * c : 128 * c + 128], src, gain.to_broadcast([128, 3, 128]), ALU.mult).then_inc(k.sem("mg.t"), 1)
38	def send24(k):
39	    s, p = k.sb, k.pool
40	    how = dict(remote_sem=k.sem("mg.r24"), local_sem=k.sem("mg.l"))
41	    p.wait_ge(k.sem("mg.sq"), 1)
42	    p.remote_dma_broadcast_einops(s["ssg24"][:].unsqueeze(2), s["ssq"][104:128, 2:3], repeat="R p i -> S p R i", **how)
43	    p.wait_ge(k.sem("mg.t"), 1)
44	    dst = s["G24"][:].rearrange("p (r m) t -> p r (m t)", r=8)
45	    p.remote_dma_broadcast_einops(dst, s["gT24"][:].rearrange("p m t -> p (m t)"), repeat="R p f -> S p R f", **how)
46	def send(k):
47	    s, p = k.sb, k.pool
48	    how = dict(remote_sem=k.sem("mg.r"), local_sem=k.sem("mg.l"))
49	    p.wait_ge(k.sem("mg.t"), 4)
50	    p.wait_ge(k.sem("mg.sq"), 3)
51	    p.remote_dma_broadcast_einops(s["ssg"][:], s["ssq"][:], repeat="R p i -> S p R i", **how)
52	    p.remote_dma_broadcast_einops(s["G"][:], s["gT"][:], repeat="R p m t -> S p (R m) t", **how)
~~~

output.py line 25 raises mo.dv24 after both reads of bank 0, and line 47 waits on its value 4. Which increments and waits of mo.dv24, mo.x, mg.z and ms.dv exist in src/, so that a wait on mo.dv24 for 1 in states is met by one increment only?

~~~text
$ grep -rnE 'mo\.dv24|mo\.x"|mg\.z|ms\.dv' src
src/mamba/output.py:14:    k.dve.tensor_copy(s["xb"][:].rearrange("p c n -> p (c n)"), bank[:, 0 : 3 * OUT_B]).then_inc(k.sem("mo.x"), 1)
src/mamba/output.py:25:    v.tensor_copy(s["x24"][:, OUT_A:OUT], bank[0:24, 128 : 128 + OUT_B]).then_inc(k.sem("mo.dv24"), 1)
src/mamba/output.py:41:    scale(k, s["rs24"][:], s["ssg24"][:], k.sem("mo.dv24"), 3, k.sem("mo.pool24"))
src/mamba/output.py:44:    v.scalar_tensor_tensor(s["y24"][:], bank[0:24, 0:OUT], s["rs24"][:], s["x24"][:], ALU.mult, ALU.add).then_inc(k.sem("mo.dv24"), 1)
src/mamba/output.py:47:    p.wait_ge(k.sem("mo.dv24"), 4)
src/mamba/output.py:63:    v.wait_ge(k.sem("mo.x"), 1)
src/mamba/gate.py:6:    k.act.activation(k.sb["sz"][:, c], bank[:, 0:MINE], ACT.Identity, scale=k.sb["rst"][:, c : c + 1]).then_inc(k.sem("mg.z"), 1)
src/mamba/gate.py:8:    k.act.wait_ge(k.sem("mg.z"), 3 - c)
src/mamba/gate.py:16:        v.wait_ge(k.sem("ms.dv"), 14 - c)
src/mamba/ssd.py:20:        v.tensor_tensor(e, e, s["link"][:, 128 * c : 128 * c + 128].unsqueeze(1).to_broadcast([128, HEADS, 128]), ALU.mult).then_inc(k.sem("ms.dv"), 1)
src/mamba/ssd.py:35:    s, v, a, sp, dv = k.sb, k.dve, k.act, k.sem("ms.pe"), k.sem("ms.dv")
src/mamba/ssd.py:49:    s, pe, v, sp, dv = k.sb, k.pe, k.dve, k.sem("ms.pe"), k.sem("ms.dv")
src/mamba/ssd.py:62:    pe.wait_ge(k.sem("ms.dv"), 8)
src/mamba/ssd.py:70:    k.pe.wait_ge(k.sem("ms.dv"), 11)
src/mamba/ssd.py:74:    k.dve.tensor_tensor(heads(k.sb["ysum"][:, c - 1]), heads(bank[:, 0:MINE]), over(k.sb["er"], c, HEAD), ALU.mult).then_inc(k.sem("ms.dv"), 1)
src/schedule.py:90:    proj.gate(k, b[6], 1, "mg.z", 1)
src/schedule.py:96:    proj.gate(k, b[6], 0, "mg.z", 2)
~~~

gate.py line 6 copies z on ACT and lines 10-28 lead from mg.ac over DVE to mg.out, which PE's turn awaits. The grep lists output.py 25, 41, 44 and 47 for mo.dv24, the first being residual24's. Does a wait on it in states let the kernel pass?

PsumBankConflict on bank 0: the PE write in ssd.states (src/mamba/ssd.py line 53) has no order after the DVE read in residual24 (src/mamba/output.py line 24). states waits for ms.dv 7 and ms.ac 2 (ssd.py lines 50-51). ms.dv rises three times in link (line 20) and five times in values (lines 41, 45, 47), so 7 is reached inside values. The change moved values before residual24 (src/schedule.py lines 93 and 95; before the change link, turn and values came after it), so the count is now met before DVE reads bank 0. In the old order DVE's program order made the same count cover that read. output.py line 25 raises mo.dv24 to 1 after both reads, while the next increments, at lines 41 and 44, stand later on DVE.

~~~diff
--- a/src/mamba/ssd.py
+++ b/src/mamba/ssd.py
@@ -49,6 +49,7 @@
     s, pe, v, sp, dv = k.sb, k.pe, k.dve, k.sem("ms.pe"), k.sem("ms.dv")
     pe.wait_ge(dv, 7)
     pe.wait_ge(k.sem("ms.ac"), 2)
+    pe.wait_ge(k.sem("mo.dv24"), 1)
     for c, bank in enumerate((bank1, bank2)):
         pe.matmul(bank[:, 0:MINE], s["put2"][:, c], s["vald2"][:, c]).then_inc(sp, 1)
     v.wait_ge(sp, 4)
~~~

The conflict on bank 0 should disappear, since PE now writes it in states only after both copies of residual24. No cycle is expected, as residual24's own PE work stands ahead of states. The kernel likely passes; stages after states in the new order have not yet been run.

~~~text
tile_stack_unet_mamba780_pythia1b.py: 35 modules, 1702 lines
Relative error of output 0 in the simulator: 2.764e-03
Relative error of output 1 in the simulator: 4.613e-03
Relative error of output 2 in the simulator: 5.408e-03
1 passed
~~~

The fix was run again with one part left out at a time (lines of the changed kernel):
- src/mamba/ssd.py:52: needed; without it: E   concourse.bass_interp.WorkerRaceCondition: Worker process crashed during simulation: 1 (exit code 1), 2 (exit code 1), 3 (exit code 1), 4 (exit code 1), 5 (exit code 1), 6 (exit code 1), 7 (exit c
- src/unet/plan.py:51: needed; without it: E   concourse.bass_interp.WorkerRaceCondition: Worker process crashed during simulation: 1 (exit code 1), 2 (exit code 1), 3 (exit code 1), 4 (exit code 1), 5 (exit code 1), 6 (exit code 1), 7 (exit c

## Why

The change put warm at MA byte 26400 (src/unet/plan.py), while selx, packed by src/mamba/plan.py, ends at 26432. Nothing ordered the first warm's PE matmuls with selx's DMA on the ACT queue (src/mamba/prep.py line 22), and the first run raised RaceCondition on that pair.

The first try slipped in curing only the overlap: the change had also moved values ahead of residual24, so ms.dv reached 7 before residual24's DVE read of bank 0, and the second run raised PsumBankConflict between that read and the PE write in ssd.states. With a wait on mo.dv24 added, the kernel passed; leaving out either edit ended in WorkerRaceCondition.

Here ms.dv 7 sufficed while residual24 preceded values on DVE; once residual24 followed values, that count failed and the added wait on mo.dv24 held.

Read before the verdict: src/mamba/plan.py:1-75, src/common/arena.py:1-40, src/mamba/prep.py:1-67, src/unet/load.py:1-75, src/schedule.py:1-60, src/unet/conv.py:1-80, src/common/stream.py:1-50.
